# Will this change to a Trainium2 kernel pass its check?

The kernel runs 3 model parts in a row (starcoder3, gmlpb, pe) on the 8 cores of one Trainium2 chip. It is written with Tile and Bass and kept as a source tree under src/, which a build step joins into one file. The check builds it, runs it in the instruction-level simulator with the race detector on, and compares the outputs with a reference. The source before the change passes.

## The change

~~~diff
--- a/src/gmlp/enter.py
+++ b/src/gmlp/enter.py
@@ -44,7 +44,7 @@
             pe.wait(s.m["ghT"], s.m["win", b, side])
             for k in range(4):
                 for h in (0, 1):
-                    last = pe.e.matmul(ps[64 * h : 64 * h + 64, :256], lhsT=s.ghT[:, k], rhs=s.win[b][:, k, c + 256 * h : c + 256 * h + 256], start=False, stop=k == 3)
+                    last = pe.e.matmul(ps[64 * h : 64 * h + 64, :256], lhsT=s.ghT[:, k], rhs=s.win[b][:, c // 256 + h, k], start=False, stop=k == 3)
             act.wait(pe.mark(last), *s.m.get("uv_free", []))
             for h in (0, 1):
                 g = act.mark(act.e.activation(s.uv[to, 512 * j + 256 * h : 512 * j + 256 * h + 256], ps[64 * h : 64 * h + 64, :256], ACT.Gelu_apprx_tanh))
--- a/src/gmlp/gate.py
+++ b/src/gmlp/gate.py
@@ -58,7 +58,7 @@
     for k in range(12):
         pe.wait(thirds[k // 4])
         for h in (0, 1):
-            last = pe.e.matmul(ps[64 * h : 64 * h + 64, :256], lhsT=s.gpT[:, k], rhs=s.wout[b][:, k, 256 * h : 256 * h + 256], start=False, stop=k == 11)
+            last = pe.e.matmul(ps[64 * h : 64 * h + 64, :256], lhsT=s.gpT[:, k], rhs=s.wout[b][:, h, k], start=False, stop=k == 11)
     done = pe.mark(last)
     dve.wait(done)
     act.wait(done)
--- a/src/gmlp/order.py
+++ b/src/gmlp/order.py
@@ -7,39 +7,36 @@
     x, ready = s.y0[:64, :512], list(s.m["y0", 0])
     for b in (0, 1):
         enter.norm_in(s, b, x, ready)
-        if b == 0:
-            down.send(s, 0, 4, 1)
         fill(s, 11)
         enter.turn(s, b, ring)
         enter.seed(s, b, big)
         fill(s, 2)
         enter.project(s, b, big)
         if b == 0:
-            plan.load_win1(s, 1, (0, 1), [s.m["sv"], (s.pe, s.pe.n)])
-            down.own(s, 0, range(4, 5), s.down_ring, s.act)
+            plan.load_win(s, 1, 1, (0, 1), [s.m["sv"], (s.pe, s.pe.n)])
         else:
             down.settle(s)
-            down.send(s, 1, after=s.m["sv"])
-        fill(s, 8)
+            down.send(s, 0, 4, 1, after=s.m["sv"])
+            eplan.load(s, ("w_k", "w_q"), [s.m["sv"], s.m["wu_over"]])
+        fill(s, 7)
         pos.turn(s, b, ring)
-        fill(s, 8)
+        fill(s, 2)
         gate.mix(s, b, big)
         if b == 0:
-            plan.load_win1(s, 1, (2, 3), [s.m["gate"]])
-            plan.load_win1(s, 0, range(4), ())
+            plan.load_win(s, 1, 1, (2, 3), [s.m["gate"]])
+            plan.load_win(s, 1, 0, range(4), ())
             plan.load_rest1(s)
-            down.send_rows(s, 0, [s.m["gate"]])
         else:
-            down.send(s, 2, after=s.m["gate"])
+            down.own(s, 0, range(4, 5), s.down_ring, s.act)
         gate.seed(s, b, big, x, ready)
-        fill(s, 15)
+        fill(s, 12 - 2 * b)
         out = (s.gX, s.y1)[b]
         ready = gate.leave(s, b, s.banks.ring(1, 2, 3), out)
         x = out
-    eplan.load(s, ("w_up",), [s.m["gate"]])
+    eplan.load(s, ("w_v", "w_o"), [s.m["gate"]])
     gate.send(s, ready)
     down.settle(s)
-    eplan.load(s, ("w_down",), [s.m["all1", 0]])
+    eplan.load(s, ("w_up", "w_down"), [s.m["all1", 0]])
     eplan.load_scale(s, s.els, "ls_a", None)
     eplan.load_scale(s, s.elm, "ls_m", None)
     s.m["block1_over"] = [(s.pe, s.pe.n), (s.dve, s.dve.n), (s.act, s.act.n)]
--- a/src/gmlp/plan.py
+++ b/src/gmlp/plan.py
@@ -2,10 +2,13 @@
 from src.common.plan import region
 from src.gmlp.config import N
 def place(s):
-    s.win = [region(s, "F").take(f"win{b}", [128, 4, 3072]) for b in (0, 1)]
-    s.wout = [region(s, "C", 6144).take("wout0", [128, 12, 512]), region(s, "E", 15360).take("wout1", [128, 12, 512])]
+    s.win = [region(s, "F").take(f"win{b}", [128, 12, 4, 256]) for b in (0, 1)]
+    s.wout = [x.take(f"wout{b}", [128, 2, 12, 256]) for b, x in enumerate((region(s, "C", 6144), region(s, "E", 15360)))]
     d = region(s, "D")
     s.wpos_raw = d.take("wpos_raw", [128, 4, 512])
+    s.gs = [d.take(f"gs{b}", [128, 192]) for b in (0, 1)]
+    s.bs = [d.take(f"bs{b}", [128, 192]) for b in (0, 1)]
+    s.rows_a = d.take("rows_a", [128, 1024])
     old = region(s, "G", s.xown_byte)
     s.posT = [old.take(f"posT{b}", [128, 4, 512]) for b in (0, 1)]
     s.gX = d.take("gX", [64, 512])
@@ -13,34 +16,34 @@
     s.uv = d.take("uv", [128, 1536])
     s.sv, s.mixed = d.take("sv", [128, 4, 192]), d.take("mixed", [128, 4, 192])
     s.gate, s.gpT = d.take("gate", [64, 8, 192]), d.take("gpT", [128, 12, 64])
-    s.gs = [d.take(f"gs{b}", [128, 192]) for b in (0, 1)]
-    s.bs = [d.take(f"bs{b}", [128, 192]) for b in (0, 1)]
-    s.rows_a, s.rows_c = d.take("rows_a", [128, 1024]), region(s, "D", 28672).take("rows_c", [128, 1024])
-    s.y1 = region(s, "D", 27648).take("y1", [64, 512])
     s.gsm = d.take("gsm", [128, 48], F32)
+    d.at_ = max(d.at_, d.first + 20 * 1024)
+    s.rows_c, s.y1 = d.take("rows_c", [128, 1024]), d.take("y1", [64, 512])
+    assert d.at_ <= d.first + 24 * 1024
     s.bin_rows, s.bout_rows = [s.rows_a, s.rows_c], [s.rows_a[96:97, :512], s.rows_a[96:97, 512:]]
 def load_first(s, after):
     st, ins = s.stream, s.ins
-    s.m["win", 0, 0] = s.m["win", 0, 1] = st.slices(s.win[0], rows(ins[N + "w_in0"]), 1, after)
-    s.m["wout", 0] = st.slices(s.wout[0], rows(ins[N + "w_out0"]), 6)
+    s.sp.wait(*after)
+    for side in (1, 0):
+        load_win(s, 0, side, range(4), ())
+    for b in (0, 1):
+        s.m["wout", b] = [st.load(s.wout[b][:, h], rows(ins[N + f"w_out{b}"])[:, :, 256 * h : 256 * h + 256]) for h in (0, 1)]
 def _rows(s, out, b):
     return [s.stream.load(out[32 * i : 32 * i + 1, :], b[i * 1024 : (i + 1) * 1024].unsqueeze(0)) for i in range(3)]
-def load_second(s, up_over, quiet):
+def load_second(s, after):
     st, ins = s.stream, s.ins
-    s.sp.wait(*up_over)
+    s.sp.wait(*after)
     s.m["bin", 0] = _rows(s, s.rows_a, ins[N + "b_in0"])
-    s.sp.wait(*quiet)
     s.m["wpos", 0] = st.load(s.wpos_raw, rows(ins[N + "w_pos0"]))
     s.m["bout"] = [st.load(s.bout_rows[b], ins[N + f"b_out{b}"].unsqueeze(0)) for b in (0, 1)]
     s.m["gsbs"] = []
     for b in (0, 1):
         s.m["gsbs"] += [st.load(s.gs[b], ins[N + f"g_s{b}"].partition_broadcast(128)), st.load(s.bs[b], ins[N + f"b_s{b}"].partition_broadcast(128))]
-    s.m["wout", 1] = st.slices(s.wout[1], rows(ins[N + "w_out1"]), 6)
-def load_win1(s, side, ks, after):
+def load_win(s, b, side, ks, after):
     s.sp.wait(*after)
-    w, c = rows(s.ins[N + "w_in1"]), slice(1536 * side, 1536 * side + 1536)
+    w = rows(s.ins[N + f"w_in{b}"]).rearrange("p k (c f) -> p k c f", f=256)
     for k in ks:
-        s.m.setdefault(("win", 1, side), []).append(s.stream.load(s.win[1][:, k : k + 1, c], w[:, k : k + 1, c]))
+        s.m.setdefault(("win", b, side), []).append(s.stream.load(s.win[b][:, 6 * side : 6 * side + 6, k], w[:, k, 6 * side : 6 * side + 6]))
 def load_rest1(s):
     s.m["bin", 1] = _rows(s, s.rows_c, s.ins[N + "b_in1"])
     s.m["wpos", 1] = s.stream.load(s.wpos_raw, rows(s.ins[N + "w_pos1"]), s.m["pos_turned", 0])
--- a/src/gmlp/pos.py
+++ b/src/gmlp/pos.py
@@ -10,7 +10,7 @@
             last = pe.e.transpose(half(ps)[:, r * 128 : (r + 1) * 128], s.wpos_raw[:, p, r * 128 : (r + 1) * 128], s.c["ident"])
         done = pe.mark(last)
         reads.append(done)
-        clock.wait(done, s.m["residual_sent"], s.m["h_read"], s.m["folded", 0])
+        clock.wait(done, s.m["residual_sent"], s.m["h_read"], s.m["folded", 0, 0] if b else None)
         out, src = s.posT[b][:, :, p * 128 : (p + 1) * 128], half(ps)[:, :512].rearrange("p (r q) -> p r q", r=4)
         mark = clock.mark(clock.e.copy(out, src) if clock is s.act else clock.e.tensor_copy(out, src))
         ring.give(i, mark)
--- a/src/pe/mlp.py
+++ b/src/pe/mlp.py
@@ -7,7 +7,7 @@
         b, ps = ring.take(pe)
         pe.wait(s.m["e", "w_up"], s.m["eh2"])
         for k in range(8):
-            last = pe.e.matmul(ps[:, :T], lhsT=s.ew["w_up"][:, k, m * 128 : (m + 1) * 128], rhs=s.eh2[:, k], start=k == 0, stop=k == 7)
+            last = pe.e.matmul(ps[:, :T], lhsT=s.ew["w_up"][:, m, k], rhs=s.eh2[:, k], start=k == 0, stop=k == 7)
         blocks.append((b, ps[:, :T], pe.mark(last)))
     rstd, shift = s.espread[:, 0], s.espread[:, 1]
     dve.wait(*s.m["spread"], s.m["egw"])
@@ -29,7 +29,7 @@
             b, ps = ring.take(pe)
             pe.wait(s.m["e", "w_down"], s.m["ehid"])
             for k in range(4):
-                last = pe.e.matmul(ps, lhsT=s.ehid[:, k, t * 128 : (t + 1) * 128], rhs=s.ew["w_down"][:, k, j * 512 : (j + 1) * 512], start=k == 0, stop=k == 3)
+                last = pe.e.matmul(ps, lhsT=s.ehid[:, k, t * 128 : (t + 1) * 128], rhs=s.ew["w_down"][:, 2 * j : 2 * j + 2, k], start=k == 0, stop=k == 3)
             done = pe.mark(last)
             clock = s.dve if t % 2 else s.act
             clock.wait(done, *s.m["block1_over"])
--- a/src/pe/order.py
+++ b/src/pe/order.py
@@ -5,26 +5,26 @@
 from src.star.order import fill
 def run(s):
     B = s.banks.ring
-    own = lambda j, ring=s.down_ring, clock=s.act: down.own(s, j, range(5), ring, clock)
+    own = lambda j, ring: down.own(s, j, range(5), ring, s.act)
     consts.build_late(s)
     s.preload(ACT.Exp)
     qkv.tables(s, B(1, 2))
     fill(s, 31)
-    own(1)
     enter.own_columns(s, s.pid["pool"])
     plan.store_y1(s)
-    down.send(s, 3, after=s.m["all1", 0])
+    down.settle(s)
+    down.send(s, 1, after=s.m["all1", 0])
+    down.send_rows(s, 0)
+    down.send(s, 2)
     enter.normalise(s, [B(i) for i in (1, 2, 3, 4)])
-    down.send(s, 4)
     fill(s, 5)
     big, small = B(1, 2), B(3, 4)
-    sr, tr, mr = B(0, 7), B(3, 4), B(1)
+    sr, tr, mr = B(0, 2), B(3, 4), B(1)
     k, q = qkv.block(s, "w_k", big), qkv.block(s, "w_q", big)
     qkv.evacuate(s, "w_k", k, big, small)
     v = qkv.block(s, "w_v", big)
     qkv.evacuate(s, "w_q", q, big, small)
     qkv.evacuate(s, "w_v", v, big, small)
-    s.down_ring = B(5, 6, 2)
     for u in range(9):
         if u < 6:
             attend.scores(s, u, sr)
@@ -34,31 +34,40 @@
             attend.finish(s, u - 1)
         if u == 1:
             qkv.turn_v(s, small)
+        if u == 6:
+            down.settle(s)
+            down.send(s, 3)
         if u in (5, 8):
             attend.product(s, (u - 5) // 3, mr)
         if 2 <= u < 8:
             attend.turn(s, u - 2, tr)
     attend.send(s)
     s.preload(ACT.Gelu_apprx_tanh)
-    fill(s, 99)
-    down.settle(s)
-    own_ring, out_ring = B(0, 5), B(1, 2)
+    own_ring, out_ring = B(0, 1), B(2, 3)
+    own(1, own_ring)
     own(2, own_ring)
-    down.send_rows(s, 1, [s.m["emixall"]])
-    down.send(s, 5)
-    own(3, own_ring)
+    fill(s, 4)
     out.weight_sums(s, B(4))
     for t in range(3):
         out.tile(s, t, out_ring)
     out.send_stats(s)
-    out.send_x2(s, B(3))
-    own(4, own_ring)
-    out.statistics(s, [B(6), B(7)])
-    down.send_rows(s, 2, [s.m["eh2"]])
+    out.send_x2(s, B(4))
+    fill(s, 19)
+    out.statistics(s, [B(3), B(4)])
+    fill(s, 6)
+    down.settle(s)
+    down.send_rows(s, 1, [s.m["eh2"]])
+    down.send(s, 4)
+    own(3, own_ring)
+    fill(s, 99)
+    down.settle(s)
+    down.send(s, 5)
     mlp.up(s, B(1, 2, 3, 4))
     out.send_residual(s)
+    own(4, own_ring)
+    down.send_rows(s, 2)
+    mlp.down(s, B(4, 5, 6, 7))
     own(5, own_ring)
     down.send_rows(s, 3)
-    mlp.down(s, B(4, 5, 6, 7))
     mlp.own(s, B(1, 2))
 
--- a/src/pe/out.py
+++ b/src/pe/out.py
@@ -10,7 +10,7 @@
     pe.e.matmul(o, lhsT=s.c["ones"][0:1, :], rhs=s.ebo, start=True, stop=False)
     pe.wait(s.m["emixall"])
     for k in range(8):
-        last = pe.e.matmul(o, lhsT=s.emixall[:, k, t * 128 : (t + 1) * 128], rhs=s.ew["w_o"][:, k], start=False, stop=k == 7)
+        last = pe.e.matmul(o, lhsT=s.emixall[:, k, t * 128 : (t + 1) * 128], rhs=s.ew["w_o"][:, 0, k], start=False, stop=k == 7)
     done = pe.mark(last)
     slot, d = s.ehn.take(dve)
     dve.wait(done, s.m["els_a"], s.m["exown"])
@@ -45,7 +45,7 @@
     pe.wait(ready, s.m["e", "w_up"])
     for m in range(4):
         for k in range(8):
-            last = pe.e.matmul(ps[:, 2 * m : 2 * m + 2], lhsT=s.ew["w_up"][:, k, m * 128 : (m + 1) * 128], rhs=s.egb[:, k], start=k == 0, stop=k == 7)
+            last = pe.e.matmul(ps[:, 2 * m : 2 * m + 2], lhsT=s.ew["w_up"][:, m, k], rhs=s.egb[:, k], start=k == 0, stop=k == 7)
     done = pe.mark(last)
     dve.wait(done)
     dve.wait(dve.mark(dve.e.tensor_copy(s.egw, ps[:, :8].rearrange("p (m v) -> p m v", m=4))))
--- a/src/pe/plan.py
+++ b/src/pe/plan.py
@@ -5,7 +5,7 @@
 from src.pe.config import N, T, D, TILES
 def place(s):
     f, a, c, d = region(s, "F"), region(s, "A"), region(s, "C", 6144), region(s, "D")
-    s.ew = {n: a.take("e" + n, [128, k, m]) for n, k, m in (("w_k", 8, 128), ("w_q", 8, 128), ("w_v", 8, 128), ("w_o", 8, 128), ("w_up", 8, 512), ("w_down", 4, D))}
+    s.ew = {n: a.take("e" + n, sh) for n, sh in (("w_k", [128, 1, 8, 128]), ("w_q", [128, 1, 8, 128]), ("w_v", [128, 1, 8, 128]), ("w_o", [128, 1, 8, 128]), ("w_up", [128, 4, 8, 128]), ("w_down", [128, 4, 4, 256]))}
     s.all1 = c.take("all1", [128, 4, 512])
     s.emixall = c.take("emixall", [128, 8, T])
     s.els = c.take("els", [128, 128])
@@ -31,7 +31,7 @@
     s.elm = region(s, "E", 28672).take("elm", [48, D])
     s.ebo = region(s, "F", 24 * 1024 + 1536).take("ebo", [1, 128])
     s.all2 = [s.nc.dram_tensor(f"all2_{h}", [T, 512], s.y2.dtype) for h in range(2)]
-    s.out1 = s.nc.dram_tensor("out1", [512, 512], s.y2.dtype)
+    s.out1 = s.nc.dram_tensor("out1", [2, 512, 256], s.y2.dtype)
     g = region(s, "G", 2304, 4864)
     s.ecos, s.esin = g.take("ecos", [128, T]), g.take("esin", [128, T])
     s.eraw = [g.take(f"eraw{i}", [128, TILES, 32]) for i in range(2)]
@@ -51,9 +51,13 @@
 def load(s, names, after):
     s.sp.wait(*after)
     for n in names:
-        s.m["e", n] = s.stream.slices(s.ew[n], rows(s.ins[N + n]), 8)
+        w, src = s.ew[n], rows(s.ins[N + n])
+        f = w.shape[3]
+        s.m["e", n] = [s.stream.load(w[:, c], src[:, :, f * c : f * c + f]) for c in range(w.shape[1])]
 def load_scale(s, out, name, after):
     s.m["e" + name] = s.stream.load(out, s.ins[N + name].partition_broadcast(out.shape[0]), [after])
 def store_y1(s):
-    s.m["out1"] = s.stream.load(s.out1[:, :].rearrange("(i p) f -> p i f", p=128), s.all1, [s.m["all1", 0], s.m["all1", 3]])
+    ready = [s.m["all1", 0], s.m["all1", 3]]
+    for c in range(2):
+        s.m["out1"] = s.stream.load(s.out1[c].rearrange("(i p) f -> p i f", p=128), s.all1[:, :, 256 * c : 256 * c + 256], ready)
 
--- a/src/pe/qkv.py
+++ b/src/pe/qkv.py
@@ -11,7 +11,7 @@
     pe.wait(s.m["e", name])
     for k in (0, 4, 2, 6, 1, 5, 3, 7):
         pe.wait(s.m["ehT"][k])
-        last = pe.e.matmul(ps[:, :T], lhsT=s.ew[name][:, k], rhs=s.ehT[:, k], start=k == 0, stop=k == 7)
+        last = pe.e.matmul(ps[:, :T], lhsT=s.ew[name][:, 0, k], rhs=s.ehT[:, k], start=k == 0, stop=k == 7)
     return i, ps, pe.mark(last)
 def evacuate(s, name, acc, ring, rot_ring):
     i, ps, ready = acc
--- a/src/schedule.py
+++ b/src/schedule.py
@@ -50,9 +50,8 @@
 def finish(s, done):
     s.pool.wait(*s.exchange.last)
     s.pool.mark(s.pool.e.nop())
-    shown = {"out1": s.out1[:, :]}
-    for name, tensors in (("all0", s.all0), ("all2", s.all2)):
-        shown |= {(name, i): t[:, :] for i, t in enumerate(tensors)}
+    shown = {"out1": s.out1[:, :, :]}
+    shown |= {("all0", i): t[:, :, :] for i, t in enumerate(s.all0)} | {("all2", i): t[:, :] for i, t in enumerate(s.all2)}
     for key, t in shown.items():
         count, n = s.m[key]
         done[count.sem, n] = [t]
@@ -61,10 +60,12 @@
         done[e.sem, e.n] = []
     done[s.act.sem, s.act.n] = rest + [b[:] for b in s.arena.banks]
 def store(nc, s, outs):
+    by_columns = lambda t: t.rearrange("c t f -> t c f")
     for r, (f, n) in enumerate(down.ROWS):
-        nc.sync.dma_start(out=outs[0][:, f * 512 : (f + n) * 512], in_=s.all0[r][:, :])
+        out = outs[0][:, f * 512 : (f + n) * 512]
+        nc.sync.dma_start(out=out.rearrange("t (c f) -> t c f", f=256), in_=by_columns(s.all0[r][:, :, :]))
         if r == 0:
-            nc.sync.dma_start(out=outs[1], in_=s.out1[:, :])
+            nc.sync.dma_start(out=outs[1].rearrange("t (c f) -> t c f", f=256), in_=by_columns(s.out1[:, :, :]))
     for h in range(2):
         nc.sync.dma_start(out=outs[2][:, 512 * h : 512 * h + 512], in_=s.all2[h][:, :])
 
--- a/src/star/config.py
+++ b/src/star/config.py
@@ -4,5 +4,5 @@
 SCALE = 0.088388348
 A, B = (0, 384), (384, 256)
 PASSES = (A, B)
-CHUNKS = ((0, 2), (2, 3))
+CHUNKS = ((0, 2), (2, 2), (4, 1))
 
--- a/src/star/down.py
+++ b/src/star/down.py
@@ -6,18 +6,21 @@
 ROWS = ((0, 1), (1, 2), (3, 2), (5, 1))
 def place(s):
     b = region(s, "B")
-    s.wd = [b.take(f"wd{j}", [128, 6, 512]) for j in range(6)]
+    s.wd = [b.take(f"wd{j}", [128, 2, 6, 256]) for j in range(6)]
     s.bd80 = region(s, "E").take("bd80", [80, D])
     s.part = [region(s, "E", 5120 * (j % SLOTS)).take(f"part{j}", [128, TILES, 512]) for j in range(6)]
-    s.got = [region(s, "G", s.xown_byte).take("got0", [128, TILES, 512])]
+    s.got = [region(s, "G", s.xown_byte + 4096).take("got0", [128, TILES, 512])]
     s.got += [region(s, "B", 6144 * (j - 1)).take(f"got{j}", [128, TILES, 512]) for j in range(1, 5)]
     s.got += [region(s, "D", 14336).take("got5", [128, TILES, 512])]
     s.y0 = region(s, "C").take("y0", [80, D])
-    s.all0 = [s.nc.dram_tensor(f"all0_{r}", [640, 512 * n], s.y0.dtype) for r, (_, n) in enumerate(ROWS)]
-def load(s, after):
+    s.all0 = [s.nc.dram_tensor(f"all0_{r}", [2 * n, 640, 256], s.y0.dtype) for r, (_, n) in enumerate(ROWS)]
+def load(s, blocks, after):
+    s.sp.wait(*after)
+    for j in blocks:
+        c = 512 * j
+        s.m["wd", j] = [s.stream.load(s.wd[j][:, h], rows(s.ins[N + "w_down"])[:, :, c + 256 * h : c + 256 * h + 256]) for h in range(2)]
+def load_bias(s, after):
     s.m["bd80"] = s.stream.load(s.bd80, s.ins[N + "b_down"].partition_broadcast(80), after)
-    w = rows(s.ins[N + "w_down"])
-    s.m["wd"] = [s.stream.load(s.wd[j], w[:, :, 512 * j : 512 * j + 512]) for j in range(6)]
 def send_residual(s):
     s.m["x2s"] = s.exchange.scatter("x2", s.x2s, s.x2, "R (S p) i f -> S (i p) R f", [s.m["x2", t] for t in range(TILES)])
     s.m["residual_sent"] = s.exchange.read
@@ -29,11 +32,11 @@
     pe = s.pe
     c = next(i for i, (f, n) in enumerate(CHUNKS) if f <= t < f + n)
     b, ps = ring.take(pe)
-    pe.wait(s.m["hid", c], s.m["wd"][j])
+    pe.wait(s.m["hid", c], s.m["wd", j])
     for k in range(6):
         if k:
             yield
-        last = pe.e.matmul(ps, lhsT=s.hid[:, k, t * 128 : (t + 1) * 128], rhs=s.wd[j][:, k], start=k == 0, stop=k == 5)
+        last = pe.e.matmul(ps, lhsT=s.hid[:, k, t * 128 : (t + 1) * 128], rhs=s.wd[j][:, :, k], start=k == 0, stop=k == 5)
     done = pe.mark(last)
     def empty():
         over = (s.m["mixall_read"], s.m.get("x2b"), s.m["part_sent", j - SLOTS] if j >= SLOTS else None)
@@ -64,11 +67,11 @@
     out, src = s.y0[first:rows, js], ps[first:]
     done = clock.mark(clock.e.copy(out, src) if clock is s.act else clock.e.tensor_copy(out, src))
     ring.give(b, done)
-    s.m["folded", j] = mark
+    s.m["folded", j, tiles[0]] = mark
     s.m["y0", j] = [*s.m.get(("y0", j), []), done]
 def send_rows(s, r, after=()):
     f, w = ROWS[r]
-    out = s.all0[r][:, :].rearrange("(i s p) f -> s i p f", s=8, p=16)
+    out = s.all0[r][:, :, :].rearrange("c (i s p) f -> s i p c f", s=8, p=16)
     ready = [*(m for j in range(f, f + w) for m in s.m["y0", j]), *after]
     s.m["all0", r] = s.exchange.to_root(f"y0_{r}", lambda rank: [(out[rank], s.y0[:, f * 512 : (f + w) * 512])], ready)
 
--- a/src/star/order.py
+++ b/src/star/order.py
@@ -107,6 +107,8 @@
     wo = B(0, 1)
     for _ in range(5):
         next(s.attention)
+    kv_over = [*(s.m["acc", 1, j] for j in range(3)), s.m["vT", 1], s.m["kv_read", 1], s.m["rows_gone"]]
+    s.sp.wait(*kv_over)
     for t in range(5):
         for third, _ in enumerate(out.tile(s, t, wo)):
             next(s.attention, None)
@@ -115,45 +117,50 @@
         norm2.send_stats(s, t)
         if t:
             norm2.normalise(s, t - 1)
+        if t < 4:
+            down.load(s, [t], [s.m["mixall", t]])
     s.preload(ACT.Gelu_apprx_tanh)
     s.m["mixall_read"] = [(s.pe, s.pe.n)]
     attention_over = [(s.pe, s.pe.n), (s.dve, s.dve.n), (s.act, s.act.n), (s.pool, s.pool.n), *s.m["mix_read"]]
+    down.load_bias(s, s.m["mixall_read"])
+    down.load(s, [4], ())
     ring = B(2, 3, 4)
-    up.block(s, 0, 0, ring)
-    norm2.turn(s, 2, s.flip_ring)
-    norm2.normalise(s, 4)
-    up.block(s, 0, 1, ring)
-    norm2.turn(s, 3, s.flip_ring)
-    up.block(s, 0, 2, ring)
-    norm2.turn(s, 4, s.flip_ring)
-    down.send_residual(s)
-    for m in range(3, 6):
-        up.block(s, 0, m, ring)
-    down.load(s, [s.m["h2", 4], *s.m["mixall_read"], *(s.m["acc", 1, j] for j in range(3)), s.m["vT", 1], s.m["kv_read", 1]])
-    gplan.load_first(s, attention_over)
-    down.add_bias(s)
     s.down_ring = B(5, 6, 7, 0)
     for m in range(6):
-        up.block(s, 1, m, ring)
-        if m == 4:
-            for t in range(2):
-                _partial(s, t)
+        _whole(s, up.block(s, 0, m, ring))
+        if m < 3:
+            norm2.turn(s, 2 + m, s.flip_ring)
+        if m == 0:
+            norm2.normalise(s, 4)
+        if m == 2:
+            down.send_residual(s)
+    up0_over = [(s.pe, s.pe.n)]
+    down.load(s, [5], [s.m["h2", 4]])
+    gplan.load_first(s, attention_over)
+    gplan.load_second(s, up0_over)
+    eplan.load_early(s, [(s.act, s.act.n)])
+    down.add_bias(s)
+    for m in range(6):
+        _whole(s, up.block(s, 1, m, ring))
+        if m == 1:
+            for t in (0, 1):
+                _whole(s, down.partial(s, 0, t, s.down_ring, (s.dve, s.act)[t]))
             down.send(s, 0, 0, 2)
-    up_over = [(s.pe, s.pe.n), (s.act, s.act.n)]
     for t in (2, 3):
-        _partial(s, t)
+        _whole(s, down.partial(s, 0, t, s.down_ring, (s.dve, s.act)[t - 2]))
     down.send(s, 0, 2, 2)
-    gplan.load_second(s, up_over, s.m["got", 0])
-    eplan.load_early(s, up_over)
-    eplan.load(s, ("w_k", "w_q", "w_v", "w_o"), ())
     s.bulk = _bulk(s)
-    fill(s, 11)
+    fill(s, 13)
     down.own(s, 0, range(4), s.down_ring, s.act)
-def _partial(s, t):
-    for _ in down.partial(s, 0, t, s.down_ring, (s.dve, s.act)[t % 2]):
+def _whole(s, steps):
+    for _ in steps:
         pass
     down.settle(s)
 def _bulk(s):
+    for m in range(6):
+        down.settle(s)
+        yield from up.block(s, 2, m, s.down_ring)
+    s.m["wu_over"] = (s.pe, s.pe.n)
     for j, t in [(0, 4)] + [(j, t) for j in range(1, 6) for t in range(5)]:
         down.settle(s)
         yield from down.partial(s, j, t, s.down_ring, s.act)
--- a/src/star/up.py
+++ b/src/star/up.py
@@ -15,10 +15,15 @@
     b, ps = ring.take(pe)
     pe.wait(*(s.m["h2", t] for t in range(f, f + n)))
     for k in range(24):
+        if k and k % 4 == 0:
+            yield
         pe.wait(s.m["wu"][k])
         last = pe.e.matmul(ps[:, :w], lhsT=s.wu[:, k, m * 128 : (m + 1) * 128], rhs=s.h2[:, f : f + n, k // 3, k % 3], start=k == 0, stop=k == 23)
     done = pe.mark(last)
-    act.wait(done)
-    s.m["hid", c] = act.mark(act.e.activation(s.hid[:, m, t0 : t0 + w], ps[:, :w], ACT.Gelu_apprx_tanh, bias=col(s, N + "b_up", m), scale=1.0))
-    ring.give(b, s.m["hid", c])
+    def empty():
+        act.wait(done)
+        s.m["hid", c] = act.mark(act.e.activation(s.hid[:, m, t0 : t0 + w], ps[:, :w], ACT.Gelu_apprx_tanh, bias=col(s, N + "b_up", m), scale=1.0))
+        ring.give(b, s.m["hid", c])
+    s.unsettled = empty
+    yield
 
~~~

## Review

The diff places win, wout, gs, bs, rows_a, wd and got through region(s, letter, offset), so the bytes they share depend on that helper and on each call of it. Which calls of region does src/ hold, and where is region defined?

~~~text
$ grep -rnE 'region\(|xown_byte|\.at_|kv_read|rows_gone|load_early' src
src/pe/plan.py:7:    f, a, c, d = region(s, "F"), region(s, "A"), region(s, "C", 6144), region(s, "D")
src/pe/plan.py:12:    under = lambda x, name, shape, dtype=F32: region(s, "F", x).take(name, shape, dtype)
src/pe/plan.py:13:    at = a.at_ - a.first
src/pe/plan.py:14:    s.etmp = Ring([region(s, "A", at + 3072 * i).take(f"etmp{i}", [128, 2, T], F32) for i in range(2)])
src/pe/plan.py:16:    s.erows = under(f.at_ - f.first, "erows", [2, 2, T], BF)
src/pe/plan.py:19:    s.espread = under(f.at_ - f.first, "espread", [128, 2, T])
src/pe/plan.py:23:    s.ewide = [None, under(f.at_ - f.first, "ewide1", [128, TILES, 128], BF)]
src/pe/plan.py:28:    assert f.at_ - f.first <= 24 * 1024
src/pe/plan.py:29:    s.ejunk = region(s, "F", 24 * 1024 + 1792).take("ejunk", [128, 128])
src/pe/plan.py:31:    s.elm = region(s, "E", 28672).take("elm", [48, D])
src/pe/plan.py:32:    s.ebo = region(s, "F", 24 * 1024 + 1536).take("ebo", [1, 128])
src/pe/plan.py:35:    g = region(s, "G", 2304, 4864)
src/pe/plan.py:38:    q = region(s, "G", s.xown_byte, s.xown_byte + 4096)
src/pe/plan.py:39:    r = region(s, "G", s.xown_byte + 8192, s.q_byte)
src/pe/plan.py:46:def load_early(s, after):
src/schedule.py:29:    g = s.g = region(s, "G")
src/schedule.py:37:    early = s.early = region(s, "B", 28 * 1024)
src/schedule.py:43:    s.q_byte = g.at_ - g.first
src/common/arena.py:23:        self.arena, self.first, self.last, self.at_ = arena, first, last, first
src/common/arena.py:28:        t = self.arena.at(name, self.at_, shape, dtype)
src/common/arena.py:29:        self.at_ += (n + 31) // 32 * 32
src/common/arena.py:30:        assert self.at_ <= self.last, (name, self.at_, self.last)
src/common/arena.py:33:        self.at_ = self.first
src/common/plan.py:12:def region(s, span, first=0, last=None):
src/gmlp/plan.py:5:    s.win = [region(s, "F").take(f"win{b}", [128, 4, 3072]) for b in (0, 1)]
src/gmlp/plan.py:6:    s.wout = [region(s, "C", 6144).take("wout0", [128, 12, 512]), region(s, "E", 15360).take("wout1", [128, 12, 512])]
src/gmlp/plan.py:7:    d = region(s, "D")
src/gmlp/plan.py:9:    old = region(s, "G", s.xown_byte)
src/gmlp/plan.py:18:    s.rows_a, s.rows_c = d.take("rows_a", [128, 1024]), region(s, "D", 28672).take("rows_c", [128, 1024])
src/gmlp/plan.py:19:    s.y1 = region(s, "D", 27648).take("y1", [64, 512])
src/star/down.py:8:    b = region(s, "B")
src/star/down.py:10:    s.bd80 = region(s, "E").take("bd80", [80, D])
src/star/down.py:11:    s.part = [region(s, "E", 5120 * (j % SLOTS)).take(f"part{j}", [128, TILES, 512]) for j in range(6)]
src/star/down.py:12:    s.got = [region(s, "G", s.xown_byte).take("got0", [128, TILES, 512])]
src/star/down.py:13:    s.got += [region(s, "B", 6144 * (j - 1)).take(f"got{j}", [128, TILES, 512]) for j in range(1, 5)]
src/star/down.py:14:    s.got += [region(s, "D", 14336).take("got5", [128, TILES, 512])]
src/star/down.py:15:    s.y0 = region(s, "C").take("y0", [80, D])
src/star/first.py:7:    f, b, d = region(s, "F"), region(s, "B"), region(s, "D")
src/star/first.py:12:    s.ln_junk = region(s, "D", 18432).take("ln_junk", [128, D])
src/star/norm2.py:9:    t = region(s, "G", 2304, 2304 + 2560)
(56 lines in all)
~~~

The grep placed region at src/common/plan.py:12 and its calls in src/pe/plan.py, src/gmlp/plan.py, src/star/down.py, src/star/first.py, src/star/norm2.py and src/schedule.py; 16 further lines stayed hidden, so the list is not complete. What are the spans of the letters in src/common/plan.py that region reads?

~~~text
$ cat -n src/common/plan.py | sed -n '1,40p'
1	from src.common.arena import Region
2	from src.common.kit import KB
3	SPANS = {
4	    "G": (0, 30),
5	    "A": (30, 66),
6	    "B": (66, 102),
7	    "C": (102, 120),
8	    "D": (120, 150),
9	    "E": (150, 180),
10	    "F": (180, 206),
11	}
12	def region(s, span, first=0, last=None):
13	    a, b = SPANS[span]
14	    return Region(s.arena, a * KB + first, a * KB + last if last else b * KB)
~~~

The grep of region calls showed src/pe/plan.py:7-46 placing tiles in A, C, D, E, F and G beside those of the diff, with load_early at line 46, which the diff now starts earlier. Which tiles does load_early write, and at which offsets of which span do they lie?

~~~text
$ cat -n src/pe/plan.py | sed -n '1,62p'
1	from src.common import softmax
2	from src.common.clock import Ring
3	from src.common.kit import BF, F32, rows
4	from src.common.plan import region
5	from src.pe.config import N, T, D, TILES
6	def place(s):
7	    f, a, c, d = region(s, "F"), region(s, "A"), region(s, "C", 6144), region(s, "D")
8	    s.ew = {n: a.take("e" + n, [128, k, m]) for n, k, m in (("w_k", 8, 128), ("w_q", 8, 128), ("w_v", 8, 128), ("w_o", 8, 128), ("w_up", 8, 512), ("w_down", 4, D))}
9	    s.all1 = c.take("all1", [128, 4, 512])
10	    s.emixall = c.take("emixall", [128, 8, T])
11	    s.els = c.take("els", [128, 128])
12	    under = lambda x, name, shape, dtype=F32: region(s, "F", x).take(name, shape, dtype)
13	    at = a.at_ - a.first
14	    s.etmp = Ring([region(s, "A", at + 3072 * i).take(f"etmp{i}", [128, 2, T], F32) for i in range(2)])
15	    s.ehT, s.eh2 = a.take("ehT", [128, 8, T]), a.take("eh2", [128, 8, T])
16	    s.erows = under(f.at_ - f.first, "erows", [2, 2, T], BF)
17	    s.eq, s.ek, s.evT = (f.take(n, [128, T]) for n in ("eq", "ek", "evT"))
18	    s.ev = f.take("ev", [128, TILES, 128])
19	    s.espread = under(f.at_ - f.first, "espread", [128, 2, T])
20	    s.exn = Ring([f.take(f"exn{i}", [128, 512]) for i in range(3)])
21	    s.epT = Ring([f.take(f"epT{i}", [128, TILES, T]) for i in range(2)])
22	    s.e_soft = softmax.rings(f, "esm", T)
23	    s.ewide = [None, under(f.at_ - f.first, "ewide1", [128, TILES, 128], BF)]
24	    s.ehown, s.emix = f.take("ehown", [128, T]), f.take("emix", [128, T])
25	    s.ex2, s.exown = f.take("ex2", [128, TILES, 128]), f.take("exown", [128, TILES, 128])
26	    s.ehid, s.ex2s = f.take("ehid", [128, 4, T]), f.take("ex2s", [48, 8, 128])
27	    s.ehn = Ring([f.take(f"ehn{i}", [128, 128]) for i in range(2)])
28	    assert f.at_ - f.first <= 24 * 1024
29	    s.ejunk = region(s, "F", 24 * 1024 + 1792).take("ejunk", [128, 128])
30	    s.epart, s.egot, s.y2 = d.take("epart", [128, TILES, D]), d.take("egot", [128, TILES, D]), d.take("y2", [48, D])
31	    s.elm = region(s, "E", 28672).take("elm", [48, D])
32	    s.ebo = region(s, "F", 24 * 1024 + 1536).take("ebo", [1, 128])
33	    s.all2 = [s.nc.dram_tensor(f"all2_{h}", [T, 512], s.y2.dtype) for h in range(2)]
34	    s.out1 = s.nc.dram_tensor("out1", [512, 512], s.y2.dtype)
35	    g = region(s, "G", 2304, 4864)
36	    s.ecos, s.esin = g.take("ecos", [128, T]), g.take("esin", [128, T])
37	    s.eraw = [g.take(f"eraw{i}", [128, TILES, 32]) for i in range(2)]
38	    q = region(s, "G", s.xown_byte, s.xown_byte + 4096)
39	    r = region(s, "G", s.xown_byte + 8192, s.q_byte)
40	    s.ewide[0] = r.take("ewide0", [128, TILES, 128])
41	    s.e_rope = [Ring([x.take(f"erope_{n}{i}", [128, T]) for i in range(2)]) for n, x in zip("sab", (q, q, r))]
42	    s.est, s.egot_st, s.etot = q.take("est", [128, TILES, 2], F32), q.take("egot_st", [128, 8, TILES, 2], F32), q.take("etot", [128, TILES, 2], F32)
43	    s.egb, s.egw, s.evals = q.take("egb", [128, 8, 2]), q.take("egw", [128, 4, 2], F32), q.take("evals", [128, TILES, 2], F32)
44	    s.ehilo = q.take("ehilo", [128, TILES, 2, 2])
45	    s.esmall, s.eln = q.take("esmall", [128, 3, TILES], F32), q.take("eln", [128, TILES, 8], F32)
46	def load_early(s, after):
47	    st, ins = s.stream, s.ins
48	    s.m["etab"] = [st.load(r, ins[N + n].rearrange("(p t) w -> p t w", p=128), after) for n, r in zip(("cos", "sin"), s.eraw)]
49	    s.m["ebo"] = st.load(s.ebo, ins[N + "b_o"].unsqueeze(0))
50	    s.m["ebd"] = st.load(s.rows_c[96:97, :], ins[N + "b_down"].unsqueeze(0))
51	def load(s, names, after):
52	    s.sp.wait(*after)
53	    for n in names:
54	        s.m["e", n] = s.stream.slices(s.ew[n], rows(s.ins[N + n]), 8)
55	def load_scale(s, out, name, after):
56	    s.m["e" + name] = s.stream.load(out, s.ins[N + name].partition_broadcast(out.shape[0]), [after])
57	def store_y1(s):
58	    s.m["out1"] = s.stream.load(s.out1[:, :].rearrange("(i p) f -> p i f", p=128), s.all1, [s.m["all1", 0], s.m["all1", 3]])
~~~

Spans start at G 0, A 30, B 66, C 102, D 120, E 150 and F 180 KB. load_early writes eraw in G from 2304 after ecos and esin, ebo in F, and rows_c row 96. The first grep put a norm2 region at G 2304 to 4864 too. Which norm2 tiles lie there, and which engines use them last?

~~~text
$ cat -n src/star/norm2.py | sed -n '1,80p'
1	from src.common import norm
2	from src.common.banks import half
3	from src.common.clock import Ring
4	from src.common.kit import F32, ALU
5	from src.common.plan import region
6	from src.common.vectors import col
7	from src.star.config import N, TILES, D
8	def place(s):
9	    t = region(s, "G", 2304, 2304 + 2560)
10	    s.norm_st = t.take("norm_st", [128, TILES, 2], F32)
11	    s.norm_got = [t.take(f"norm_got{i}", [128, 8, 2], F32) for i in range(TILES)]
12	    s.norm_c = [t.take(f"norm_c{i}", [128, 7], F32) for i in range(TILES)]
13	    s.hn = Ring([t.take(f"hn{i}", [128, 384]) for i in range(2)])
14	    s.hown = [s.g.take(f"hown{i}", [128, 3, 128]) for i in range(TILES)]
15	    s.h2 = region(s, "D").take("h2", [128, TILES, 8, 3, 128])
16	def send_stats(s, t):
17	    s.m["stats", t] = s.exchange.gather(f"st{t}", s.norm_got[t], s.norm_st[:, t], "R p t -> S p R t", [s.m["x2", t]])
18	def normalise(s, t):
19	    dve, c = s.dve, s.norm_c[t]
20	    norm.finish1(s, s.norm_got[t], c, D, s.m["stats", t])
21	    slot, hn = s.hn.take(dve)
22	    mark = dve.mark(dve.e.tensor_scalar(hn, s.x2[:, t], c[:, 0:1], c[:, 3:4], ALU.subtract, ALU.mult))
23	    s.m["hn", t] = (slot, hn, mark)
24	def turn(s, t, ring):
25	    pe = s.pe
26	    slot, hn, mark = s.m["hn", t]
27	    b, ps = ring.take(pe)
28	    pe.wait(mark)
29	    for m in range(3):
30	        last = pe.e.transpose(half(ps)[:, m * 128 : (m + 1) * 128], hn[:, m * 128 : (m + 1) * 128], s.c["ident"])
31	    done = pe.mark(last)
32	    s.hn.give(slot, done)
33	    s.dve.wait(done)
34	    for m in range(3):
35	        mark = s.dve.mark(s.dve.e.tensor_scalar(s.hown[t][:, m], half(ps)[:, m * 128 : (m + 1) * 128], col(s, N + "g_m", m), col(s, N + "b_m", m), ALU.mult, ALU.add))
36	    ring.give(b, mark)
37	    s.m["h2", t] = s.exchange.gather(f"h{t}", s.h2[:, t], s.hown[t], "R p h t -> S p R h t", [mark])
38	    s.m["h_read"] = [*s.m.get("h_read", []), s.exchange.read]
~~~

The diff drops up_over in src/star/order.py, passes up0_over to load_second and issues load_early with only the ACT count. What else stands in that file ahead of these loads, and which engine counts were taken where?

~~~text
$ cat -n src/star/order.py | sed -n '85,164p'
85	    s.attention = units
86	def _small_loads(s):
87	    raw = Count(s.tc, "tables_raw")
88	    for t, n in ((s.ga, "g_a"), (s.ba, "b_a")):
89	        raw.add(s.act.e.dma_start(out=t, in_=s.ins[N + n].rearrange("(p k) -> p k", p=128)), 16)
90	    for t, n in zip(s.raw_tables, ("cos", "sin")):
91	        s.m["tables_raw"] = raw.add(s.act.e.dma_start(out=t, in_=s.ins[N + n].rearrange("(p t) w -> p t w", p=128)), 16)
92	def _units(s):
93	    for u in range(18):
94	        if u < 15:
95	            attend.scores(s, u, s.score_ring)
96	            attend.start(s, u, s.score_ring)
97	        if u >= 3 and u % 3 == 2:
98	            attend.product(s, (u - 5) // 3, s.mix_ring)
99	            attend.send(s, (u - 5) // 3)
100	        if 1 <= u < 16:
101	            attend.finish(s, u - 1)
102	        if 2 <= u < 17:
103	            attend.turn(s, u - 2, s.flip_ring)
104	        yield
105	def back(s):
106	    B = s.banks.ring
107	    wo = B(0, 1)
108	    for _ in range(5):
109	        next(s.attention)
110	    for t in range(5):
111	        for third, _ in enumerate(out.tile(s, t, wo)):
112	            next(s.attention, None)
113	            if t in (2, 3) and third == 0:
114	                norm2.turn(s, t - 2, s.flip_ring)
115	        norm2.send_stats(s, t)
116	        if t:
117	            norm2.normalise(s, t - 1)
118	    s.preload(ACT.Gelu_apprx_tanh)
119	    s.m["mixall_read"] = [(s.pe, s.pe.n)]
120	    attention_over = [(s.pe, s.pe.n), (s.dve, s.dve.n), (s.act, s.act.n), (s.pool, s.pool.n), *s.m["mix_read"]]
121	    ring = B(2, 3, 4)
122	    up.block(s, 0, 0, ring)
123	    norm2.turn(s, 2, s.flip_ring)
124	    norm2.normalise(s, 4)
125	    up.block(s, 0, 1, ring)
126	    norm2.turn(s, 3, s.flip_ring)
127	    up.block(s, 0, 2, ring)
128	    norm2.turn(s, 4, s.flip_ring)
129	    down.send_residual(s)
130	    for m in range(3, 6):
131	        up.block(s, 0, m, ring)
132	    down.load(s, [s.m["h2", 4], *s.m["mixall_read"], *(s.m["acc", 1, j] for j in range(3)), s.m["vT", 1], s.m["kv_read", 1]])
133	    gplan.load_first(s, attention_over)
134	    down.add_bias(s)
135	    s.down_ring = B(5, 6, 7, 0)
136	    for m in range(6):
137	        up.block(s, 1, m, ring)
138	        if m == 4:
139	            for t in range(2):
140	                _partial(s, t)
141	            down.send(s, 0, 0, 2)
142	    up_over = [(s.pe, s.pe.n), (s.act, s.act.n)]
143	    for t in (2, 3):
144	        _partial(s, t)
145	    down.send(s, 0, 2, 2)
146	    gplan.load_second(s, up_over, s.m["got", 0])
147	    eplan.load_early(s, up_over)
148	    eplan.load(s, ("w_k", "w_q", "w_v", "w_o"), ())
149	    s.bulk = _bulk(s)
150	    fill(s, 11)
151	    down.own(s, 0, range(4), s.down_ring, s.act)
152	def _partial(s, t):
153	    for _ in down.partial(s, 0, t, s.down_ring, (s.dve, s.act)[t % 2]):
154	        pass
155	    down.settle(s)
156	def _bulk(s):
157	    for j, t in [(0, 4)] + [(j, t) for j in range(1, 6) for t in range(5)]:
158	        down.settle(s)
159	        yield from down.partial(s, j, t, s.down_ring, s.act)
160	def fill(s, n):
161	    down.settle(s)
162	    for _ in range(n):
163	        next(s.bulk, None)
~~~

norm2 line 15 puts h2 over D from its first byte, and hn1 at 2304+1312 meets eraw; chunk 0's ACT mark follows the turn(3) reads on PE. Open hazards: wpos_raw, gs, bs, rows_a and rows_c over h2; wd over K/V tiles; win over F. Where does gmlp place rows_c, with every take before it?

~~~text
$ cat -n src/gmlp/plan.py | sed -n '1,50p'
1	from src.common.kit import F32, rows
2	from src.common.plan import region
3	from src.gmlp.config import N
4	def place(s):
5	    s.win = [region(s, "F").take(f"win{b}", [128, 4, 3072]) for b in (0, 1)]
6	    s.wout = [region(s, "C", 6144).take("wout0", [128, 12, 512]), region(s, "E", 15360).take("wout1", [128, 12, 512])]
7	    d = region(s, "D")
8	    s.wpos_raw = d.take("wpos_raw", [128, 4, 512])
9	    old = region(s, "G", s.xown_byte)
10	    s.posT = [old.take(f"posT{b}", [128, 4, 512]) for b in (0, 1)]
11	    s.gX = d.take("gX", [64, 512])
12	    s.gxn, s.ghT = d.take("gxn", [64, 512]), d.take("ghT", [128, 4, 64])
13	    s.uv = d.take("uv", [128, 1536])
14	    s.sv, s.mixed = d.take("sv", [128, 4, 192]), d.take("mixed", [128, 4, 192])
15	    s.gate, s.gpT = d.take("gate", [64, 8, 192]), d.take("gpT", [128, 12, 64])
16	    s.gs = [d.take(f"gs{b}", [128, 192]) for b in (0, 1)]
17	    s.bs = [d.take(f"bs{b}", [128, 192]) for b in (0, 1)]
18	    s.rows_a, s.rows_c = d.take("rows_a", [128, 1024]), region(s, "D", 28672).take("rows_c", [128, 1024])
19	    s.y1 = region(s, "D", 27648).take("y1", [64, 512])
20	    s.gsm = d.take("gsm", [128, 48], F32)
21	    s.bin_rows, s.bout_rows = [s.rows_a, s.rows_c], [s.rows_a[96:97, :512], s.rows_a[96:97, 512:]]
22	def load_first(s, after):
23	    st, ins = s.stream, s.ins
24	    s.m["win", 0, 0] = s.m["win", 0, 1] = st.slices(s.win[0], rows(ins[N + "w_in0"]), 1, after)
25	    s.m["wout", 0] = st.slices(s.wout[0], rows(ins[N + "w_out0"]), 6)
26	def _rows(s, out, b):
27	    return [s.stream.load(out[32 * i : 32 * i + 1, :], b[i * 1024 : (i + 1) * 1024].unsqueeze(0)) for i in range(3)]
28	def load_second(s, up_over, quiet):
29	    st, ins = s.stream, s.ins
30	    s.sp.wait(*up_over)
31	    s.m["bin", 0] = _rows(s, s.rows_a, ins[N + "b_in0"])
32	    s.sp.wait(*quiet)
33	    s.m["wpos", 0] = st.load(s.wpos_raw, rows(ins[N + "w_pos0"]))
34	    s.m["bout"] = [st.load(s.bout_rows[b], ins[N + f"b_out{b}"].unsqueeze(0)) for b in (0, 1)]
35	    s.m["gsbs"] = []
36	    for b in (0, 1):
37	        s.m["gsbs"] += [st.load(s.gs[b], ins[N + f"g_s{b}"].partition_broadcast(128)), st.load(s.bs[b], ins[N + f"b_s{b}"].partition_broadcast(128))]
38	    s.m["wout", 1] = st.slices(s.wout[1], rows(ins[N + "w_out1"]), 6)
39	def load_win1(s, side, ks, after):
40	    s.sp.wait(*after)
41	    w, c = rows(s.ins[N + "w_in1"]), slice(1536 * side, 1536 * side + 1536)
42	    for k in ks:
43	        s.m.setdefault(("win", 1, side), []).append(s.stream.load(s.win[1][:, k : k + 1, c], w[:, k : k + 1, c]))
44	def load_rest1(s):
45	    s.m["bin", 1] = _rows(s, s.rows_c, s.ins[N + "b_in1"])
46	    s.m["wpos", 1] = s.stream.load(s.wpos_raw, rows(s.ins[N + "w_pos1"]), s.m["pos_turned", 0])
~~~

The first grep showed src/common/arena.py lines 23 to 33. How does the arena make a tensor at an address, and does it free or lock an overlapped one?

~~~text
$ cat -n src/common/arena.py | sed -n '1,45p'
1	from src.common.kit import BF, F32, KB
2	SBUF_BYTES = 206 * KB
3	WIDTH = {BF: 2, F32: 4}
4	class Arena:
5	    def __init__(self, nc, stack):
6	        self.nc, self.placed, self.names = nc, [], set()
7	        self.start = (nc.sbuf_base + 31) // 32 * 32
8	        self.slab = stack.enter_context(nc.sbuf_tensor("slab", [128, SBUF_BYTES // 2], BF))
9	        assert nc.sbuf_base >= self.start + SBUF_BYTES
10	        self.banks = [stack.enter_context(nc.psum_tensor(f"bank{i}", [128, 512], F32)) for i in range(8)]
11	    def at(self, name, byte, shape, dtype=BF):
12	        n = WIDTH[dtype]
13	        for s in shape[1:]:
14	            n *= s
15	        assert byte % 32 == 0 and byte + n <= SBUF_BYTES, (name, byte, n)
16	        assert name not in self.names, name
17	        self.names.add(name)
18	        t = self.nc.alloc_sbuf_tensor_at(name, list(shape), dtype, offset=self.start + byte)
19	        self.placed.append(t)
20	        return t[tuple(slice(None) for _ in shape)]
21	class Region:
22	    def __init__(self, arena, first, last):
23	        self.arena, self.first, self.last, self.at_ = arena, first, last, first
24	    def take(self, name, shape, dtype=BF):
25	        n = WIDTH[dtype]
26	        for s in shape[1:]:
27	            n *= s
28	        t = self.arena.at(name, self.at_, shape, dtype)
29	        self.at_ += (n + 31) // 32 * 32
30	        assert self.at_ <= self.last, (name, self.at_, self.last)
31	        return t
32	    def reset(self):
33	        self.at_ = self.first
~~~

load_early now sits ahead of the chunk 1 loop in the diff of src/star/order.py, with one ACT wait taken after chunk 0. Where do the stream's load and its waits get defined, which constants set TILES, and who else uses rows_c, h2 and ebd?

~~~text
$ grep -rnE 'class Stream|def load\(|def slices|def wait\(|TILES *[,=].*=|TILES = |s\.rows_c|s\.h2\b|"ebd"|unsettled|def settle' src
src/pe/config.py:2:T, D, TILES = 384, 1024, 3
src/pe/mlp.py:43:    bias = (s.c["ones"][96:97, :48], s.rows_c[96:97, :], s.m["ebd"])
src/pe/plan.py:50:    s.m["ebd"] = st.load(s.rows_c[96:97, :], ins[N + "b_down"].unsqueeze(0))
src/pe/plan.py:51:def load(s, names, after):
src/common/clock.py:14:    def wait(self, *marks):
src/common/stream.py:3:class Stream:
src/common/stream.py:8:    def load(self, out, in_, after=()):
src/common/stream.py:15:    def slices(self, out, in_, step, after=()):
src/common/vectors.py:12:def load(s):
src/build.py:158:def load(name):
src/gmlp/plan.py:18:    s.rows_a, s.rows_c = d.take("rows_a", [128, 1024]), region(s, "D", 28672).take("rows_c", [128, 1024])
src/gmlp/plan.py:21:    s.bin_rows, s.bout_rows = [s.rows_a, s.rows_c], [s.rows_a[96:97, :512], s.rows_a[96:97, 512:]]
src/gmlp/plan.py:45:    s.m["bin", 1] = _rows(s, s.rows_c, s.ins[N + "b_in1"])
src/star/down.py:17:def load(s, after):
src/star/down.py:45:    s.unsettled = empty
src/star/down.py:47:def settle(s):
src/star/down.py:48:    empty, s.unsettled = s.unsettled, None
src/star/down.py:51:def send(s, j, t0=0, n=TILES, after=None):
src/star/config.py:3:TILES = 5
src/star/norm2.py:15:    s.h2 = region(s, "D").take("h2", [128, TILES, 8, 3, 128])
src/star/norm2.py:37:    s.m["h2", t] = s.exchange.gather(f"h{t}", s.h2[:, t], s.hown[t], "R p h t -> S p R h t", [mark])
src/star/order.py:19:    s.turn_ring, s.unsettled = B(5, 6, 7), None
src/star/up.py:9:def load(s):
src/star/up.py:19:        last = pe.e.matmul(ps[:, :w], lhsT=s.wu[:, k, m * 128 : (m + 1) * 128], rhs=s.h2[:, f : f + n, k // 3, k % 3], start=k == 0, stop=k == 23)
src/star/out.py:14:def load(s):
~~~

The grep put Stream in src/common/stream.py lines 3-15, rows_c row 96 in load_early, and TILES 5 for h2. With the diff, rows_c starts at 4096+1536+2048+1024+1024+512+3072+1536+1536+3072+1536+192 = 21184 in D, inside h2 tile 3. Does a stream load wait for anything beyond its after list?

~~~text
$ cat -n src/common/stream.py | sed -n '1,30p'
1	from src.common.clock import Count
2	RING = 10
3	class Stream:
4	    def __init__(self, tc, sp):
5	        self.sp, self.n = sp, 0
6	        self.lanes = [Count(tc, f"lane{i}") for i in range(RING)]
7	        self.last = [None] * RING
8	    def load(self, out, in_, after=()):
9	        lane = self.n % RING
10	        self.sp.wait(self.last[lane], *after)
11	        mark = self.lanes[lane].add(self.sp.e.dma_start(out=out, in_=in_), 16)
12	        self.last[lane] = mark
13	        self.n += 1
14	        return mark
15	    def slices(self, out, in_, step, after=()):
16	        marks, total = [], out.shape[1]
17	        for k in range(0, total, step):
18	            n = min(step, total - k)
19	            marks += [self.load(out[:, k : k + n], in_[:, k : k + n], after)] * n
20	        return marks
~~~

Stream is in src/common/stream.py and wait in src/common/clock.py line 14 by the last grep. The ACT count passed to load_early is the guard on the rows_c write. Does a Clock wait name the count at call time, and which engine does it hold?

~~~text
$ cat -n src/common/clock.py | sed -n '1,60p'
1	class Count:
2	    def __init__(self, tc, name):
3	        self.name, self.sem, self.n = name, tc.alloc_semaphore(name), 0
4	    def add(self, ins, by=1):
5	        ins.then_inc(self.sem, by)
6	        return self.expect(by)
7	    def expect(self, by):
8	        self.n += by
9	        return (self, self.n)
10	class Clock(Count):
11	    def __init__(self, tc, engine, name):
12	        super().__init__(tc, name)
13	        self.e, self.seen = engine, {}
14	    def wait(self, *marks):
15	        for mark in marks:
16	            if mark is None:
17	                continue
18	            if isinstance(mark, list):
19	                self.wait(*mark)
20	                continue
21	            count, n = mark
22	            if self.seen.get(count.name, 0) < n:
23	                self.e.wait_ge(count.sem, n)
24	                self.seen[count.name] = n
25	    def mark(self, ins):
26	        return self.add(ins)
27	class Ring:
28	    def __init__(self, slots):
29	        self.slots, self.credit, self.n = slots, [[] for _ in slots], 0
30	    def take(self, clock):
31	        i, slot, marks = self.open()
32	        clock.wait(*marks)
33	        return i, slot
34	    def open(self):
35	        i = self.n % len(self.slots)
36	        self.n += 1
37	        marks, self.credit[i] = self.credit[i], None
38	        assert marks is not None, "the slot's last readers come later in the program"
39	        return i, self.slots[i], marks
40	    def give(self, i, *marks):
41	        self.credit[i] = [*(self.credit[i] or []), *marks]
~~~

The clock and stream lines decide the order; what a violation is called depends on the simulator, since h2 and rows_c are two tensors that share bytes. Which messages in lib/concourse speak of races or of reads of overwritten or unwritten memory?

~~~text
$ grep -rnE '[Rr]ace (condition|detect)|[Dd]ata race|uninitialized (read|mem)|stale|RaceDetector|race_detector' lib/concourse
(library or docs, not printed)
~~~

A stream load waits only for its lane's load ten earlier and its after list, so nothing there waits for chunk 1. The last grep pointed to lib/concourse/race_detector.pyi, class RaceDetector at line 112. How does it treat a DMA write and an engine read that no semaphore orders, when one tensor overlies another?

~~~text
$ cat -n lib/concourse/race_detector.pyi | sed -n '105,180p'
(library or docs, not printed)
~~~

Those lines of lib/concourse/race_detector.pyi do not show how overlaid tensors are named. rows_c row 96 at D 21184 to 23232 lies in h2 tile 3, D 18432 to 24576, with no wait on chunk 1. Does the check report a data race there?

## Verdict

1. The change moves gs, bs, rows_a, rows_c and y1 lower in D, splits CHUNKS into tiles 0-1, 2-3 and 4, and issues gplan.load_second and eplan.load_early before chunk 1's up.block calls.
2. h2 starts D (src/star/norm2.py:15), 8*3*128*2 = 6144 bytes a tile. wpos_raw, gs, bs and rows_a end at 4096+768+768+2048 = 7680, inside tiles 0-1. Chunk 0's PE mark, up0_over, covers them: closed.
3. eraw overlaps hn1 in G. turn(3) precedes chunk 0's last block on PE, whose mark ACT awaited before the count passed to load_early: closed.
4. load_early also writes rows_c[96:97] (src/pe/plan.py:50). The takes put rows_c at 21184 to 23232. h2 tile 3 is 18432 to 24576, read over 128 partitions by up.block(s, 1, m) (src/star/up.py:19).
5. Before, rows_c lay at 28672 in tile 4, and load_early waited for up_over, PE and ACT after chunk 1, the last chunk. Now it waits for ACT after chunk 0. src/common/stream.py:10 adds only the lane's load ten earlier; the waits ahead on SP in back(), from the lines read, name nothing of chunk 1.
6. So the b_down DMA and chunk 1's reads of h2 tile 3, partition 96, are unordered. This risk weighs most and likely fires.
7. Still open: wd over K/V tiles, win and ebo over F, got0 against posT, bank rings, the exchange order. None can repair step 6. Wrong values would likely follow, but the race likely is reported first.

Forecast: data race.

## The check

~~~text
tile_stack_starcoder3_gmlpb_pe.py: 39 modules, 1835 lines
E   concourse.bass_interp.WorkerRaceCondition: Worker process crashed during simulation: 1 (exit code 1), 2 (exit code 1), 3 (exit code 1), 4 (exit code 1), 5 (exit code 1), 6 (exit code 1), 7 (exit code 1), 8 (exit code 1)
E   Worker 1 raised bass_rust.RaceCondition: Single-core race (core 0)
E   WRITE(timed_kernel/rows_c_235) without proper synchronization with prior op READ(timed_kernel/h2_151) which is PE instruction #879, but this WRITE is only synchronized with PE instructions through #736. The current op is SDMA packets on HWDGE queue of SP (qSPDynamicHW) engines 0 (#80 on engine 0).
E   Prior Instruction I-16603 :  PE Matmult out=[dt.float32@bank4_set:[[512, 128], [1, 256]]] in=[dt.bfloat16@timed_kernel/h2_151_set+7424:[[15360, 128], [3072, 2], [1, 128]], dt.bfloat16@timed_kernel/wu_170_set+8320:[[18432, 128], [1, 128]]] start_tensor_calc=False stop_tensor_calc=False tile_size=(128, 128) tile_position=(0, 0)  layer=timed_kernel
E   Current Instruction I-16419 :  SP DMACopy wait:S[lane0]>=96 out=[dt.bfloat16@timed_kernel/rows_c_235_set+98304:[[1024, 1], [1, 1024]]] in=[dt.bfloat16@pe_b_down_set:[[1024, 1], [1, 1024]]] queue=qSPDynamicHW mode=Copy oob_is_err=True cce_op=AluOpType.bypass single_packet=False ant_dge_precooked=True  update:S[lane0]+=16 layer=timed_kernel
E   Prior READ AP: PhysicalAccessPattern(ap=[[15360, 128], [3072, 2], [1, 128]], offset=7424, dtype=dt.bfloat16, dynamic_ap_info=None, memref='timed_kernel/h2_151', memsetref='timed_kernel/h2_151_set', shape_register=None, bass_ap=None)
E   Current WRITE AP: PhysicalAccessPattern(ap=[[1024, 1], [1, 1024]], offset=98304, dtype=dt.bfloat16, dynamic_ap_info=None, memref='timed_kernel/rows_c_235', memsetref='timed_kernel/rows_c_235_set', shape_register=None, bass_ap=None)
E   Shadow view of prior READ:1395
E   Shadow view of current WRITE:1483
E   Prior Instruction Traceback:
E     File "test_sim_stack_starcoder3_gmlpb_pe.py", line 1161, in test_tile_stack_starcoder3_gmlpb_pe
E       _rtest()
E     File "test_sim_stack_starcoder3_gmlpb_pe.py", line 867, in test_tile_stack_starcoder3_gmlpb_pe
E       _ret = tile_stack_starcoder3_gmlpb_pe_kernel(tc, ins, outs)
E     File "src/main.py:16, in tile_stack_starcoder3_gmlpb_pe_kernel
E       schedule__run(tc, {k: whole(v) for k, v in ins.items()}, [whole(o) for o in outs])
E     File "src/schedule.py:22, in schedule__run
E       star_order__back(s)
E     File "src/star/order.py:144, in star_order__back
E       star_order___whole(s, star_up__block(s, 1, m, ring))
E     File "src/star/order.py:156, in star_order___whole
E       for _ in steps:
E     File "src/star/up.py:21, in star_up__block
E       last = pe.e.matmul(ps[:, :w], lhsT=s.wu[:, k, m * 128 : (m + 1) * 128], rhs=s.h2[:, f : f + n, k // 3, k % 3], start=k == 0, stop=k == 23)
E   Current Instruction Traceback:
E     File "test_sim_stack_starcoder3_gmlpb_pe.py", line 1161, in test_tile_stack_starcoder3_gmlpb_pe
E       _rtest()
E     File "test_sim_stack_starcoder3_gmlpb_pe.py", line 867, in test_tile_stack_starcoder3_gmlpb_pe
E       _ret = tile_stack_starcoder3_gmlpb_pe_kernel(tc, ins, outs)
E     File "src/main.py:16, in tile_stack_starcoder3_gmlpb_pe_kernel
E       schedule__run(tc, {k: whole(v) for k, v in ins.items()}, [whole(o) for o in outs])
E     File "src/schedule.py:22, in schedule__run
E       star_order__back(s)
E     File "src/star/order.py:141, in star_order__back
E       pe_plan__load_early(s, [(s.act, s.act.n)])
E     File "src/pe/plan.py:50, in pe_plan__load_early
E       s.m["ebd"] = st.load(s.rows_c[96:97, :], ins[pe_config__N + "b_down"].unsqueeze(0))
E     File "src/common/stream.py:11, in load
E       mark = self.lanes[lane].add(self.sp.e.dma_start(out=out, in_=in_), 16)
E   caused by RuntimeError: in instruction I-16419: OpDebugInfo(OpDebugInfoData { op_name: None, tensorizer_id: None, filename: Some("tile_stack_starcoder3_gmlpb_pe.py"), lineno: Some(199), bass_funcname: Some("common_stream__Stream.load"), kernel_name: Some("test_tile_stack_starcoder3_gmlpb_pe:timed_kernel"), 
E   (The other workers' errors are in this exception's `raised`, and on stderr.)
1 failed
~~~

## Finding the cause

The race detector named the answer: load_early's write of rows_c row 96, under SP waits on PE through #736, against PE #879, chunk 1's read of h2. Where in src/star/order.py do the lines of load_early and of the chunk 1 loop now stand, and what can follow the loop?

~~~text
$ cat -n src/star/order.py | sed -n '105,175p'
105	def back(s):
106	    B = s.banks.ring
107	    wo = B(0, 1)
108	    for _ in range(5):
109	        next(s.attention)
110	    kv_over = [*(s.m["acc", 1, j] for j in range(3)), s.m["vT", 1], s.m["kv_read", 1], s.m["rows_gone"]]
111	    s.sp.wait(*kv_over)
112	    for t in range(5):
113	        for third, _ in enumerate(out.tile(s, t, wo)):
114	            next(s.attention, None)
115	            if t in (2, 3) and third == 0:
116	                norm2.turn(s, t - 2, s.flip_ring)
117	        norm2.send_stats(s, t)
118	        if t:
119	            norm2.normalise(s, t - 1)
120	        if t < 4:
121	            down.load(s, [t], [s.m["mixall", t]])
122	    s.preload(ACT.Gelu_apprx_tanh)
123	    s.m["mixall_read"] = [(s.pe, s.pe.n)]
124	    attention_over = [(s.pe, s.pe.n), (s.dve, s.dve.n), (s.act, s.act.n), (s.pool, s.pool.n), *s.m["mix_read"]]
125	    down.load_bias(s, s.m["mixall_read"])
126	    down.load(s, [4], ())
127	    ring = B(2, 3, 4)
128	    s.down_ring = B(5, 6, 7, 0)
129	    for m in range(6):
130	        _whole(s, up.block(s, 0, m, ring))
131	        if m < 3:
132	            norm2.turn(s, 2 + m, s.flip_ring)
133	        if m == 0:
134	            norm2.normalise(s, 4)
135	        if m == 2:
136	            down.send_residual(s)
137	    up0_over = [(s.pe, s.pe.n)]
138	    down.load(s, [5], [s.m["h2", 4]])
139	    gplan.load_first(s, attention_over)
140	    gplan.load_second(s, up0_over)
141	    eplan.load_early(s, [(s.act, s.act.n)])
142	    down.add_bias(s)
143	    for m in range(6):
144	        _whole(s, up.block(s, 1, m, ring))
145	        if m == 1:
146	            for t in (0, 1):
147	                _whole(s, down.partial(s, 0, t, s.down_ring, (s.dve, s.act)[t]))
148	            down.send(s, 0, 0, 2)
149	    for t in (2, 3):
150	        _whole(s, down.partial(s, 0, t, s.down_ring, (s.dve, s.act)[t - 2]))
151	    down.send(s, 0, 2, 2)
152	    s.bulk = _bulk(s)
153	    fill(s, 13)
154	    down.own(s, 0, range(4), s.down_ring, s.act)
155	def _whole(s, steps):
156	    for _ in steps:
157	        pass
158	    down.settle(s)
159	def _bulk(s):
160	    for m in range(6):
161	        down.settle(s)
162	        yield from up.block(s, 2, m, s.down_ring)
163	    s.m["wu_over"] = (s.pe, s.pe.n)
164	    for j, t in [(0, 4)] + [(j, t) for j in range(1, 6) for t in range(5)]:
165	        down.settle(s)
166	        yield from down.partial(s, j, t, s.down_ring, s.act)
167	def fill(s, n):
168	    down.settle(s)
169	    for _ in range(n):
170	        next(s.bulk, None)
~~~

The order of settle and partial decides which ACT count covers chunk 1; the earlier grep put settle in src/star/down.py at line 47 of the old file. What do settle and send do in the changed file?

~~~text
$ cat -n src/star/down.py | sed -n '1,80p'
1	from src.common.fold import fold
2	from src.common.kit import ALU, rows
3	from src.common.plan import region
4	from src.star.config import N, CHUNKS, TILES, D
5	SLOTS = 3
6	ROWS = ((0, 1), (1, 2), (3, 2), (5, 1))
7	def place(s):
8	    b = region(s, "B")
9	    s.wd = [b.take(f"wd{j}", [128, 2, 6, 256]) for j in range(6)]
10	    s.bd80 = region(s, "E").take("bd80", [80, D])
11	    s.part = [region(s, "E", 5120 * (j % SLOTS)).take(f"part{j}", [128, TILES, 512]) for j in range(6)]
12	    s.got = [region(s, "G", s.xown_byte + 4096).take("got0", [128, TILES, 512])]
13	    s.got += [region(s, "B", 6144 * (j - 1)).take(f"got{j}", [128, TILES, 512]) for j in range(1, 5)]
14	    s.got += [region(s, "D", 14336).take("got5", [128, TILES, 512])]
15	    s.y0 = region(s, "C").take("y0", [80, D])
16	    s.all0 = [s.nc.dram_tensor(f"all0_{r}", [2 * n, 640, 256], s.y0.dtype) for r, (_, n) in enumerate(ROWS)]
17	def load(s, blocks, after):
18	    s.sp.wait(*after)
19	    for j in blocks:
20	        c = 512 * j
21	        s.m["wd", j] = [s.stream.load(s.wd[j][:, h], rows(s.ins[N + "w_down"])[:, :, c + 256 * h : c + 256 * h + 256]) for h in range(2)]
22	def load_bias(s, after):
23	    s.m["bd80"] = s.stream.load(s.bd80, s.ins[N + "b_down"].partition_broadcast(80), after)
24	def send_residual(s):
25	    s.m["x2s"] = s.exchange.scatter("x2", s.x2s, s.x2, "R (S p) i f -> S (i p) R f", [s.m["x2", t] for t in range(TILES)])
26	    s.m["residual_sent"] = s.exchange.read
27	def add_bias(s):
28	    x = s.x2s.rearrange("p R f -> p (R f)")
29	    s.dve.wait(s.m["x2s"], s.m["bd80"])
30	    s.m["x2b"] = s.dve.mark(s.dve.e.tensor_tensor(x, x, s.bd80, ALU.add))
31	def partial(s, j, t, ring, clock):
32	    pe = s.pe
33	    c = next(i for i, (f, n) in enumerate(CHUNKS) if f <= t < f + n)
34	    b, ps = ring.take(pe)
35	    pe.wait(s.m["hid", c], s.m["wd", j])
36	    for k in range(6):
37	        if k:
38	            yield
39	        last = pe.e.matmul(ps, lhsT=s.hid[:, k, t * 128 : (t + 1) * 128], rhs=s.wd[j][:, :, k], start=k == 0, stop=k == 5)
40	    done = pe.mark(last)
41	    def empty():
42	        over = (s.m["mixall_read"], s.m.get("x2b"), s.m["part_sent", j - SLOTS] if j >= SLOTS else None)
43	        clock.wait(done, *over)
44	        out = s.part[j][:, t]
45	        mark = clock.mark(clock.e.copy(out, ps) if clock is s.act else clock.e.tensor_copy(out, ps))
46	        ring.give(b, mark)
47	        s.m["partial", j, t] = mark
48	    s.unsettled = empty
49	    yield
50	def settle(s):
51	    empty, s.unsettled = s.unsettled, None
52	    if empty:
53	        empty()
54	def send(s, j, t0=0, n=TILES, after=None):
55	    marks = [s.m["partial", j, t] for t in range(t0, t0 + n)]
56	    if (j, t0) == (0, 0):
57	        marks.append(s.exchange.signal("free", [s.m["residual_sent"], *s.m["h_read"]]))
58	    tiles = slice(t0, t0 + n)
59	    mark = s.exchange.scatter(f"dn{j}_{t0}", s.got[j][:, tiles], s.part[j][:, tiles], "R (S p) i f -> S (R p) i f", [*marks, after])
60	    s.m.setdefault(("got", j), []).append(mark)
61	    s.m.setdefault(("part_sent", j), []).append(s.exchange.read)
62	def own(s, j, tiles, ring, clock):
63	    js, first, rows = slice(j * 512, (j + 1) * 512), 16 * tiles[0], 16 * (tiles[-1] + 1)
64	    res = s.x2s.rearrange("p R f -> p (R f)")[:rows, js]
65	    b, ps, mark = fold(s, s.got[j], tiles, rows, s.m["got", j], ring, res, s.m["x2b"])
66	    clock.wait(mark)
67	    out, src = s.y0[first:rows, js], ps[first:]
68	    done = clock.mark(clock.e.copy(out, src) if clock is s.act else clock.e.tensor_copy(out, src))
69	    ring.give(b, done)
70	    s.m["folded", j, tiles[0]] = mark
71	    s.m["y0", j] = [*s.m.get(("y0", j), []), done]
72	def send_rows(s, r, after=()):
73	    f, w = ROWS[r]
74	    out = s.all0[r][:, :, :].rearrange("c (i s p) f -> s i p c f", s=8, p=16)
75	    ready = [*(m for j in range(f, f + w) for m in s.m["y0", j]), *after]
76	    s.m["all0", r] = s.exchange.to_root(f"y0_{r}", lambda rank: [(out[rank], s.y0[:, f * 512 : (f + w) * 512])], ready)
~~~

Moving load_early shifts where its three marks are set, so their readers must come later. Which lines of src/ read etab, ebo, ebd, eraw or up0_over?

~~~text
$ grep -rnE '"etab"|"ebo"|"ebd"|s\.eraw|up0_over|load_early|s\.ebo' src
src/pe/mlp.py:43:    bias = (s.c["ones"][96:97, :48], s.rows_c[96:97, :], s.m["ebd"])
src/pe/plan.py:32:    s.ebo = region(s, "F", 24 * 1024 + 1536).take("ebo", [1, 128])
src/pe/plan.py:37:    s.eraw = [g.take(f"eraw{i}", [128, TILES, 32]) for i in range(2)]
src/pe/plan.py:46:def load_early(s, after):
src/pe/plan.py:48:    s.m["etab"] = [st.load(r, ins[N + n].rearrange("(p t) w -> p t w", p=128), after) for n, r in zip(("cos", "sin"), s.eraw)]
src/pe/plan.py:49:    s.m["ebo"] = st.load(s.ebo, ins[N + "b_o"].unsqueeze(0))
src/pe/plan.py:50:    s.m["ebd"] = st.load(s.rows_c[96:97, :], ins[N + "b_down"].unsqueeze(0))
src/pe/qkv.py:7:    s.m["etables"] = rope.tables(s, s.eraw, s.m["etab"], TILES, 32, False, s.ewide, ring, (s.ecos, s.esin))
src/pe/out.py:9:    pe.wait(s.m["ebo"], s.m["e", "w_o"])
src/pe/out.py:10:    pe.e.matmul(o, lhsT=s.c["ones"][0:1, :], rhs=s.ebo, start=True, stop=False)
src/star/order.py:137:    up0_over = [(s.pe, s.pe.n)]
src/star/order.py:140:    gplan.load_second(s, up0_over)
src/star/order.py:141:    eplan.load_early(s, [(s.act, s.act.n)])
~~~

src/star/order.py has load_early at line 141, ahead of the chunk 1 loop at 143-148, and etab, ebo and ebd are read in src/pe/qkv.py:7, src/pe/out.py:9 and src/pe/mlp.py:43. Does the check pass with load_early issued after that loop, on the ACT count then reached?

The race detector names the write of rows_c by an SP DMA (src/pe/plan.py:50) against PE #879, a chunk 1 matmul reading h2 (src/star/up.py:21), while the write knows PE only through #736. The change moved rows_c to D 21184, inside h2 tile 3 (18432 to 24576), and issued load_early at src/star/order.py:141, before the chunk 1 loop at line 143. Its wait is the ACT count after chunk 0, which vouches for PE only up to chunk 0's last block. Issued right after the loop, the same expression is ACT's count after chunk 1's last settle, where ACT waited for that block's PE mark, so every chunk 1 read of tile 3 is over; tile 4 starts at 24576, beyond the end of rows_c at 23232.

~~~diff
--- a/src/star/order.py
+++ b/src/star/order.py
@@ -138,7 +138,6 @@
     down.load(s, [5], [s.m["h2", 4]])
     gplan.load_first(s, attention_over)
     gplan.load_second(s, up0_over)
-    eplan.load_early(s, [(s.act, s.act.n)])
     down.add_bias(s)
     for m in range(6):
         _whole(s, up.block(s, 1, m, ring))
@@ -146,6 +145,7 @@
             for t in (0, 1):
                 _whole(s, down.partial(s, 0, t, s.down_ring, (s.dve, s.act)[t]))
             down.send(s, 0, 0, 2)
+    eplan.load_early(s, [(s.act, s.act.n)])
     for t in (2, 3):
         _whole(s, down.partial(s, 0, t, s.down_ring, (s.dve, s.act)[t - 2]))
     down.send(s, 0, 2, 2)
~~~

The race between rows_c and h2 should be gone, and the kernel likely passes, since the three marks are read only in later phases. A second fault of the change, in the hazards left open by the review, such as wd over the attention tiles, remains possible but less likely.

~~~text
tile_stack_starcoder3_gmlpb_pe.py: 39 modules, 1835 lines
E   concourse.bass_interp.WorkerRaceCondition: Worker process crashed during simulation: 1 (exit code 1), 2 (exit code 1), 3 (exit code 1), 4 (exit code 1), 5 (exit code 1), 6 (exit code 1), 7 (exit code 1), 8 (exit code 1)
E   Worker 1 raised bass_rust.RaceCondition: Multi-core race on timed_kernel/got3_210: prior op issued by core 0, current op issued by core 2 (detected on core 0)
E   WRITE(timed_kernel/got3_210) without proper synchronization with prior op READ(timed_kernel/wd2_196) which is core 0 PE instruction #1394, but this WRITE is only synchronized with core 0 PE instructions through #1370.
E   Prior Instruction I-17524 :  PE Matmult wait:S[act]>=147 out=[dt.float32@bank7_set:[[512, 128], [1, 512]]] in=[dt.bfloat16@timed_kernel/wd2_196_set:[[3072, 128], [1536, 2], [1, 256]], dt.bfloat16@timed_kernel/hid_171_set+512:[[3840, 128], [1, 128]]] start_tensor_calc=True stop_tensor_calc=False tile_size=(128, 128) tile_position=(0, 0)  layer=timed_kernel
E   Current Instruction I-20571 :  PL RemoteDMABroadcastHostgenTriggerAnt wait:S[act]>=168 out=[dt.bfloat16@timed_kernel/got3_210_set:[[2560, 128], [1, 2560]]] in=[dt.bfloat16@timed_kernel/part3_204_set:[[2560, 128], [1, 2560]]] contiguous_bytes=5120 remote_sem=155 remote_sem_name=x_dn3_0 local_sem_update=SyncUpdate(sync_type='semaphore', id=117, ant_name='sent1', update_mode='sem-add-imm', update_value=16, update_reg=None) src_stride_d=4194304 src_stride_i=262144 src_stride_j=0 dst_stride_s=4194304 dst_stride_i=262144 dst_stride_j=0 dim_i=16 dim_j=1 dst_shared=False cce=0 cce_dtype=0 replica_group_size=8 port_peer_only=False  layer=timed_kernel
E   Prior READ AP: PhysicalAccessPattern(ap=[[3072, 128], [1536, 2], [1, 256]], offset=0, dtype=dt.bfloat16, dynamic_ap_info=None, memref='timed_kernel/wd2_196', memsetref='timed_kernel/wd2_196_set', shape_register=None, bass_ap=None)
E   Current WRITE AP: PhysicalAccessPattern(ap=[[2560, 16], [1, 2560]], offset=81920, dtype=dt.bfloat16, dynamic_ap_info=None, memref='timed_kernel/got3_210', memsetref='timed_kernel/got3_210_set', shape_register=None, bass_ap=None)
E   Shadow view of prior READ:1869
E   Shadow view of current WRITE:2136
E   Prior Instruction Traceback:
E     File "test_sim_stack_starcoder3_gmlpb_pe.py", line 1161, in test_tile_stack_starcoder3_gmlpb_pe
E       _rtest()
E     File "test_sim_stack_starcoder3_gmlpb_pe.py", line 867, in test_tile_stack_starcoder3_gmlpb_pe
E       _ret = tile_stack_starcoder3_gmlpb_pe_kernel(tc, ins, outs)
E     File "src/main.py:16, in tile_stack_starcoder3_gmlpb_pe_kernel
E       schedule__run(tc, {k: whole(v) for k, v in ins.items()}, [whole(o) for o in outs])
E     File "src/schedule.py:24, in schedule__run
E       pe_order__run(s)
E     File "src/pe/order.py:12, in pe_order__run
E       star_order__fill(s, 31)
E     File "src/star/order.py:170, in star_order__fill
E       next(s.bulk, None)
E     File "src/star/order.py:166, in star_order___bulk
E       yield from star_down__partial(s, j, t, s.down_ring, s.act)
E     File "src/star/down.py:39, in star_down__partial
E       last = pe.e.matmul(ps, lhsT=s.hid[:, k, t * 128 : (t + 1) * 128], rhs=s.wd[j][:, :, k], start=k == 0, stop=k == 5)
E   Current Instruction Traceback:
E     File "test_sim_stack_starcoder3_gmlpb_pe.py", line 1161, in test_tile_stack_starcoder3_gmlpb_pe
E       _rtest()
E     File "test_sim_stack_starcoder3_gmlpb_pe.py", line 867, in test_tile_stack_starcoder3_gmlpb_pe
E       _ret = tile_stack_starcoder3_gmlpb_pe_kernel(tc, ins, outs)
E     File "src/main.py:16, in tile_stack_starcoder3_gmlpb_pe_kernel
E       schedule__run(tc, {k: whole(v) for k, v in ins.items()}, [whole(o) for o in outs])
E     File "src/schedule.py:24, in schedule__run
E       pe_order__run(s)
E     File "src/pe/order.py:39, in pe_order__run
E       star_down__send(s, 3)
E     File "src/star/down.py:59, in star_down__send
E       mark = s.exchange.scatter(f"dn{j}_{t0}", s.got[j][:, tiles], s.part[j][:, tiles], "R (S p) i f -> S (R p) i f", [*marks, after])
E     File "src/common/exchange.py:32, in scatter
...
E       self.pool.e.remote_dma_broadcast_einops(out, in_, arrived.sem, lane.sem, sizes=sizes or None, **form)
E     File "concourse/bass.py", line 830, in remote_dma_broadcast_einops
E   (The other workers' errors are in this exception's `raised`, and on stderr.)
1 failed
~~~

The rows_c race is gone. Now core 2's dn3 write into got3 knows core 0's PE through #1370, not #1394, a wd2 read of fill(31). got3 and wd2 both begin at B 12288 (2*6144). How do scatter and its marks work in src/common/exchange.py, named by the traceback?

~~~text
$ cat -n src/common/exchange.py | sed -n '1,80p'
1	from concourse.replica_groups import CoreAddress, get_dma_mask_from_physical, logical_to_physical_core_id
2	from src.common.clock import Count
3	LANES = 6
4	ROOT_TOTAL = 96
5	class Exchange:
6	    def __init__(self, tc, pool):
7	        self.tc, self.pool, self.n = tc, pool, 0
8	        self.lanes = [Count(tc, f"sent{i}") for i in range(LANES)]
9	        self.last = [None] * LANES
10	    def _lane(self):
11	        i = self.n % LANES
12	        self.n += 1
13	        self.pool.wait(self.last[i])
14	        return i, self.lanes[i]
15	    def _send(self, name, out, in_, after, sizes, **form):
16	        arrived = Count(self.tc, "x_" + name)
17	        i, lane = self._lane()
18	        self.pool.wait(*after)
19	        self.pool.e.remote_dma_broadcast_einops(out, in_, arrived.sem, lane.sem, sizes=sizes or None, **form)
20	        self.last[i] = self.read = lane.expect(self.pool.e.remote_dma_broadcast_local_sem_inc)
21	        return arrived.expect(16)
22	    def signal(self, name, after=()):
23	        arrived = Count(self.tc, "x_" + name)
24	        i, lane = self._lane()
25	        self.pool.wait(*after)
26	        ins = self.pool.e.remote_sem_update_broadcast(arrived.sem, lane.sem).ins
27	        self.last[i] = lane.expect(ins.local_sem_inc())
28	        return arrived.expect(ins.remote_sem_inc())
29	    def gather(self, name, out, in_, pattern, after=(), **sizes):
30	        return self._send(name, out, in_, after, sizes, repeat=pattern)
31	    def scatter(self, name, out, in_, pattern, after=(), **sizes):
32	        return self._send(name, out, in_, after, sizes, rearrange=pattern)
33	    def to_root(self, name, parts_of, after=()):
34	        n = len(parts_of(0))
35	        return self._direct(name, lambda rank: [(0, out, in_) for out, in_ in parts_of(rank)], 16 * n, ROOT_TOTAL * n, after, True)
36	    def to_group(self, name, parts_of, after=()):
37	        near = lambda rank: [(4 * (rank // 4) + r, out, in_) for out, in_ in parts_of(rank) for r in range(4)]
38	        n = 16 * len(near(0))
39	        return self._direct(name, near, n, n, after, False)
40	    def _direct(self, name, sends_of, most, total, after, to_root):
41	        arrived = Count(self.tc, "x_" + name)
42	        i, lane = self._lane()
43	        local, arrivals = {}, [0] * 8
44	        for arm in self.pool.e.switch_core_id():
45	            for count, n in after:
46	                self.pool.e.wait_ge(count.sem, n)
47	            rank, base = arm.logical % 8, arm.logical - arm.logical % 8
48	            engines = 0
49	            for to, out, in_ in sends_of(rank):
50	                phys = logical_to_physical_core_id(base + to, arm.node_id_4)
51	                peer, mask = CoreAddress.from_physical(phys), get_dma_mask_from_physical(arm.pa.phys, phys)
52	                self.pool.e.remote_dma(out, in_, arrived.sem, lane.sem, peer.pnc, peer.rid, mask)
53	                engines += mask.bit_count()
54	                if rank not in local:
55	                    arrivals[to] += mask.bit_count()
56	            local[rank] = engines
57	            if engines < most:
58	                self.pool.e.nop().then_inc(lane.sem, most - engines)
59	            if to_root and rank:
60	                self.pool.e.nop().then_inc(arrived.sem, total)
61	        assert all(a == total or not a for a in arrivals), arrivals
62	        self.last[i] = self.read = lane.expect(most)
63	        return arrived.expect(total)
~~~

The traceback places the read in fill(31) at src/pe/order.py:12 and the write in send(s, 3) at line 39. Which sends and fills stand between them, so that an arrival there could order the two cores?

~~~text
$ cat -n src/pe/order.py | sed -n '1,75p'
1	from src.common import consts
2	from src.common.kit import ACT
3	from src.pe import attend, enter, mlp, out, plan, qkv
4	from src.star import down
5	from src.star.order import fill
6	def run(s):
7	    B = s.banks.ring
8	    own = lambda j, ring: down.own(s, j, range(5), ring, s.act)
9	    consts.build_late(s)
10	    s.preload(ACT.Exp)
11	    qkv.tables(s, B(1, 2))
12	    fill(s, 31)
13	    enter.own_columns(s, s.pid["pool"])
14	    plan.store_y1(s)
15	    down.settle(s)
16	    down.send(s, 1, after=s.m["all1", 0])
17	    down.send_rows(s, 0)
18	    down.send(s, 2)
19	    enter.normalise(s, [B(i) for i in (1, 2, 3, 4)])
20	    fill(s, 5)
21	    big, small = B(1, 2), B(3, 4)
22	    sr, tr, mr = B(0, 2), B(3, 4), B(1)
23	    k, q = qkv.block(s, "w_k", big), qkv.block(s, "w_q", big)
24	    qkv.evacuate(s, "w_k", k, big, small)
25	    v = qkv.block(s, "w_v", big)
26	    qkv.evacuate(s, "w_q", q, big, small)
27	    qkv.evacuate(s, "w_v", v, big, small)
28	    for u in range(9):
29	        if u < 6:
30	            attend.scores(s, u, sr)
31	            attend.start(s, u, sr)
32	            fill(s, 3)
33	        if 1 <= u < 7:
34	            attend.finish(s, u - 1)
35	        if u == 1:
36	            qkv.turn_v(s, small)
37	        if u == 6:
38	            down.settle(s)
39	            down.send(s, 3)
40	        if u in (5, 8):
41	            attend.product(s, (u - 5) // 3, mr)
42	        if 2 <= u < 8:
43	            attend.turn(s, u - 2, tr)
44	    attend.send(s)
45	    s.preload(ACT.Gelu_apprx_tanh)
46	    own_ring, out_ring = B(0, 1), B(2, 3)
47	    own(1, own_ring)
48	    own(2, own_ring)
49	    fill(s, 4)
50	    out.weight_sums(s, B(4))
51	    for t in range(3):
52	        out.tile(s, t, out_ring)
53	    out.send_stats(s)
54	    out.send_x2(s, B(4))
55	    fill(s, 19)
56	    out.statistics(s, [B(3), B(4)])
57	    fill(s, 6)
58	    down.settle(s)
59	    down.send_rows(s, 1, [s.m["eh2"]])
60	    down.send(s, 4)
61	    own(3, own_ring)
62	    fill(s, 99)
63	    down.settle(s)
64	    down.send(s, 5)
65	    mlp.up(s, B(1, 2, 3, 4))
66	    out.send_residual(s)
67	    own(4, own_ring)
68	    down.send_rows(s, 2)
69	    mlp.down(s, B(4, 5, 6, 7))
70	    own(5, own_ring)
71	    down.send_rows(s, 3)
72	    mlp.own(s, B(1, 2))
~~~

send(s, 3) likely needs an arrival from each core that follows its wd2 reads, and dn2's sending waits for them by the partial marks. Which lines of src/ wait for got marks or call fill?

~~~text
$ grep -rnE '"got"|fill\(s|down\.send|folded|part_sent' src
src/pe/order.py:12:    fill(s, 31)
src/pe/order.py:16:    down.send(s, 1, after=s.m["all1", 0])
src/pe/order.py:17:    down.send_rows(s, 0)
src/pe/order.py:18:    down.send(s, 2)
src/pe/order.py:20:    fill(s, 5)
src/pe/order.py:32:            fill(s, 3)
src/pe/order.py:39:            down.send(s, 3)
src/pe/order.py:49:    fill(s, 4)
src/pe/order.py:55:    fill(s, 19)
src/pe/order.py:57:    fill(s, 6)
src/pe/order.py:59:    down.send_rows(s, 1, [s.m["eh2"]])
src/pe/order.py:60:    down.send(s, 4)
src/pe/order.py:62:    fill(s, 99)
src/pe/order.py:64:    down.send(s, 5)
src/pe/order.py:68:    down.send_rows(s, 2)
src/pe/order.py:71:    down.send_rows(s, 3)
src/common/consts.py:3:def fill(s, t, value, *cuts):
src/common/consts.py:15:    s.m["ident"] = fill(s, t["ident"], 0.0, (eq, 1.0, 0, [[-1, 128]], 1))
src/common/consts.py:16:    s.m["ones"] = fill(s, t["ones"], 1.0)
src/common/consts.py:17:    s.m["rot_half"] = fill(s, t["rot_half"], 0.0, (eq, -1.0, -64, [[-1, 128]], 1), (eq, 1.0, 64, [[-1, 128]], 1))
src/common/consts.py:18:    s.m["diag"] = fill(s, t["diag"], 0.0, (ge, HIDDEN, 0, [[-1, 128]], 1))
src/common/consts.py:19:    s.m["edge"] = fill(s, t["edge"], 0.0, (gt, HIDDEN, 0, [[1, 128]], -1))
src/gmlp/pos.py:13:        clock.wait(done, s.m["residual_sent"], s.m["h_read"], s.m["folded", 0, 0] if b else None)
src/gmlp/order.py:10:        fill(s, 11)
src/gmlp/order.py:13:        fill(s, 2)
src/gmlp/order.py:19:            down.send(s, 0, 4, 1, after=s.m["sv"])
src/gmlp/order.py:21:        fill(s, 7)
src/gmlp/order.py:23:        fill(s, 2)
src/gmlp/order.py:32:        fill(s, 12 - 2 * b)
src/star/down.py:42:        over = (s.m["mixall_read"], s.m.get("x2b"), s.m["part_sent", j - SLOTS] if j >= SLOTS else None)
src/star/down.py:60:    s.m.setdefault(("got", j), []).append(mark)
src/star/down.py:61:    s.m.setdefault(("part_sent", j), []).append(s.exchange.read)
src/star/down.py:65:    b, ps, mark = fold(s, s.got[j], tiles, rows, s.m["got", j], ring, res, s.m["x2b"])
src/star/down.py:70:    s.m["folded", j, tiles[0]] = mark
src/star/order.py:136:            down.send_residual(s)
src/star/order.py:147:            down.send(s, 0, 0, 2)
src/star/order.py:151:    down.send(s, 0, 2, 2)
src/star/order.py:153:    fill(s, 13)
src/star/order.py:167:def fill(s, n):
~~~

Exchange's scatter makes Pool wait for the marks and after list, then sends; its arrival mark is what got holds. The lines between show send(s, 2) at line 18 after all wd2 partial marks, and send(s, 3) without after. Does waiting there for dn2's arrivals order got3 behind the wd2 reads?

Core 2's dn3 write into core 0's got3 meets core 0's read of wd2 (PE #1394, in fill(31) at src/pe/order.py:12); core 2 knows core 0's PE through #1370. Both tiles begin at B 12288. send(s, 3) at line 39, moved by the change, has no after list, and the partial marks speak for the sending core only. Nothing on Pool there waits for another core's wd2 reads of fill(31): all1, awaited at line 16, was sent before fill(31). dn2, at line 18, leaves a core only after Pool waited for that core's five partial(2, t) marks, each set after ACT waited for its PE block (src/star/down.py:43). Its arrival mark, s.m["got", 2], thus covers the wd2 reads of the senders.

~~~diff
--- a/src/pe/order.py
+++ b/src/pe/order.py
@@ -36,7 +36,7 @@
             qkv.turn_v(s, small)
         if u == 6:
             down.settle(s)
-            down.send(s, 3)
+            down.send(s, 3, after=s.m["got", 2])
         if u in (5, 8):
             attend.product(s, (u - 5) // 3, mr)
         if 2 <= u < 8:
~~~

The race between got3 and wd2 should be gone and the kernel likely passes. dn2 waits for nothing that dn3 brings, so no cycle should arise; its arrival likely precedes u == 6, so little time is lost. send(s, 4) likely is ordered by eh2, which is sent later on Pool than send(s, 3).

~~~text
tile_stack_starcoder3_gmlpb_pe.py: 39 modules, 1835 lines
Relative error of output 0 in the simulator: 5.228e-03
Relative error of output 1 in the simulator: 7.930e-03
Relative error of output 2 in the simulator: 8.590e-03
1 passed
~~~

The fix was run again with one part left out at a time (lines of the changed kernel):
- src/pe/order.py:39: needed; without it: E   concourse.bass_interp.WorkerRaceCondition: Worker process crashed during simulation: 1 (exit code 1), 2 (exit code 1), 3 (exit code 1), 4 (exit code 1), 5 (exit code 1), 6 (exit code 1), 7 (exit c
- src/star/order.py:141: needed; without it: E   concourse.bass_interp.WorkerRaceCondition: Worker process crashed during simulation: 1 (exit code 1), 2 (exit code 1), 3 (exit code 1), 5 (exit code 1), 6 (exit code 1), 7 (exit code 1), 8 (exit c
- src/star/order.py:149: needed; without it: E   KeyError: 'etab'

## Why

The change put rows_c inside h2 tile 3 and issued load_early before chunk 1's up.block calls; the rows_c write knew PE through #736, not the h2 read #879. With load_early after that loop, core 2's dn3 write into core 0's got3, at B 12288 like wd2, knew core 0's PE through #1370, not the wd2 read #1394. With after=s.m["got", 2] on send(s, 3) too, the check passed; leaving out that wait, or the part at src/star/order.py:141, raised WorkerRaceCondition again. The verdict was right, but the first try slipped in moving load_early alone: dn3 was still unordered with another core's wd2 read. In these runs, the rows_c and got3 writes failed where their waits stopped short of PE's reads of the old tile in those bytes, and held where they covered those reads, on whichever core.

Read before the verdict: src/common/plan.py:1-40, src/pe/plan.py:1-62, src/star/norm2.py:1-80, src/star/order.py:85-164, src/gmlp/plan.py:1-50, src/common/arena.py:1-45, src/common/stream.py:1-30, src/common/clock.py:1-60, lib/concourse/race_detector.pyi:105-180.
